# Will this change to a Trainium2 kernel pass its check?

The kernel runs 4 model parts in a row (falcon, t5enc, olmo, t5dec) on the 8 cores of one Trainium2 chip. It is written with Tile and Bass and kept as a source tree under src/, which a build step joins into one file. The check builds it, runs it in the instruction-level simulator with the race detector on, and compares the outputs with a reference. The source before the change passes.

## The change

~~~diff
--- a/src/common/constants.py
+++ b/src/common/constants.py
@@ -13,7 +13,7 @@
         self.nc, self.arena, self.at = nc, arena, TOP
         self.ident = self._tile("ident", [P, P], BF)
         self.identf = self._tile("identf", [P, P], F32)
-        self.minus_half = self._tile("minus_half", [P, 8], F32)
+        self.minus_half = self._tile("minus_half", [P, 2], F32)
         self.masks = self._tile("masks", [P, 4 * P], BF)
         self.zeros = self.masks[:, 0:P]
         self.causal = self.masks[:, 3 * P : 4 * P]
--- a/src/common/exchange.py
+++ b/src/common/exchange.py
@@ -34,10 +34,6 @@
     def covered(self, inst, name=None):
         reason = "the arrivals cover this core's own block"
         self.tc.declare_no_dep(inst.ins, group=self._key(name), reason=reason)
-        return inst
-    def unhindered(self, inst):
-        for signal in self.cc.barrier_signals:
-            self.tc.declare_no_dep(inst.ins, signal.name, reason="peers write behind a later send of this core")
         return inst
     def broadcast(self, name, dst, src, *, settle=None, **pattern):
         group = self._group(settle) if settle else None
--- a/src/common/handover.py
+++ b/src/common/handover.py
@@ -3,9 +3,8 @@
 from src.common.hw import CW
 from src.common.routes import share
 class Handed:
-    def __init__(self, tiles, own=None, arrival=None, sums=(), landings=()):
+    def __init__(self, tiles, own=None, arrival=None):
         self.tiles, self.own, self.arrival = [flat(t) for t in tiles], own, arrival
-        self.sums, self.landings = sums, landings
 def columns_to_all(ex, name, dst, src, settle=None):
     ex.gather(name, dst, src, settle=settle, **COLUMNS)
 def rows_to_all(ex, name, dst, src):
--- a/src/common/norms.py
+++ b/src/common/norms.py
@@ -18,8 +18,8 @@
     layer.nc.scalar.activation(out, sums, ACTF.Ln, scale=scale, bias=eps)
     layer.nc.scalar.activation(out, out, ACTF.Exp, scale=-0.5)
 def split_in_two(engine, out, x):
-    engine.tensor_copy(out[:, :, 0], x)
-    engine.tensor_tensor(out[:, :, 1], x, out[:, :, 0], ALU.subtract)
+    engine.tensor_copy(out[:, 0:1], x)
+    engine.tensor_tensor(out[:, 1:2], x, out[:, 0:1], ALU.subtract)
 def column_to_rows(layer, bank, summands, identity, out):
     for n, column in enumerate(summands):
         lhsT, last = column.broadcast_to([column.shape[0], P]), n == len(summands) - 1
--- a/src/common/program.py
+++ b/src/common/program.py
@@ -51,10 +51,8 @@
         return self.room.bank(key, shape, dtype, name)
     covers = False
     ex = None
-    def products(self, out, pairs, *, each=None, **how):
-        if self.covers and self.ex:
-            each = self.ex.covered
-        return products.accumulate(self, out, pairs, each=each, **how)
+    def products(self, out, pairs, **how):
+        return products.accumulate(self, out, pairs, each=self.ex.covered if self.covers and self.ex else None, **how)
     def project(self, out, w, x, columns=(0, 1), **how):
         for n, m in enumerate(columns):
             last = self.products(out[:, n, :], products.onto_columns(w, x, m), **how)
--- a/src/falcon/layer.py
+++ b/src/falcon/layer.py
@@ -6,7 +6,7 @@
 from src.falcon.attention import plan_attention, plan_exchange_mix
 from src.falcon.config import DC, NB, NS
 from src.falcon.constants import plan_constants, plan_zero_scores
-from src.falcon.mlp import plan_base, plan_down, plan_load_w_down, plan_load_w_up, plan_up
+from src.falcon.mlp import plan_down, plan_load_w_down, plan_load_w_up, plan_up
 from src.falcon.oproj import plan_ln2, plan_loads_o, plan_o_proj
 from src.falcon.output import handed, make_output_tiles, plan_output
 from src.falcon.plan import PLAN, SLOTS_DOWN, SLOTS_UP
@@ -52,20 +52,17 @@
         plan_load_w_down(self, 2, mixed, 1.8)
         plan_load_w_down(self, 3, self.up_read[3][0:1], 1.9)
         plan_load_w_down(self, 0, self.up_read[3][1:2], 2.0)
-        self.base = [plan_base(self, s, [*mixed, *self.h2_in]) for s in range(NS)]
         self.plan.run()
     def exchange_down(self):
         recv = (self.at("recv", [P, 3, DC], BF, f"recv{s}", plus=s * 3 * KB) for s in range(NS))
         self.recv = self.lands(*recv)
         make_output_tiles(self)
         return self.block(SLOTS_DOWN)
-    def down(self, beside):
-        self.down_steps, self.summed = Steps(self.tc, "down", SUMMED), {}
-        rest = [plan_down(self, s, plan_output) for s in range(NS)]
-        self.plan_last = rest.pop()
+    def down(self):
+        self.down_steps = Steps(self.tc, "down", SUMMED)
+        *rest, self.plan_last = [plan_down(self, s, plan_output) for s in range(NS)]
         for plan in rest:
             plan()
-        beside(self)
         self.plan.run()
         return handed(self)
     def finish(self):
--- a/src/falcon/mlp.py
+++ b/src/falcon/mlp.py
@@ -56,12 +56,11 @@
         )
     deps = [*k.hid_ready[s], *k.ready_down[i]]
     summed = k.op(f"{tag}.{i}.{lo}", {"pe": (mm_us(width, KF), section)}, deps, 50 + s, tag, opens=tag_of)
-    k.summed.setdefault((s, i), summed)
     a = k.op(f"{tag}.{i}.{lo}.copy", {"act": (act_us(width), lambda: None)}, [summed], 9, closes=[summed])
     landed = k.recv[s][:, i - 1, cut]
     plan = lambda rank: [(ALL_ENGINES if i == 1 else NEAR_ENGINES, part[:], [(rank ^ i, landed)])]
     send = lambda: k.ex.deliver(("part", s, i, lo), plan, [landed], settle="all")
-    b = k.send(f"{tag}.{i}.{lo}.send", send, [a], 8, 10.0)
+    b = k.send(f"{tag}.{i}.{lo}.send", send, [a], 8, 3.0)
     add = lambda: plus(k, rest[:, cut], rest[:, cut], landed)
     blocks = range(lo, lo + width, P)
     def plan_add():
@@ -80,14 +79,12 @@
     final = lambda: plus(k, k.own[s][:, cut], acc[:, :width], rest[:, cut])
     def plan_final():
         deps, ways = [prev, *(got[c] for c in range(lo, lo + width, P))], {"dve": (0.1 + dve_us(width), final)}
-        return k.op(f"{tag}.final{lo}", ways, deps, 5, tag, closes=[first], lag=1.0)
+        return k.op(f"{tag}.final{lo}", ways, deps, 5, tag, closes=[first])
     return plan_final
-def plan_base(k, s, after):
+def plan_down(k, s, output):
     rest = k.at("rest", [P, DC], F32, f"rest{s}", plus=s * 2 * KB)
     add = lambda: plus(k, rest[:], k.x2[s][:], k.b_down[:])
-    return rest, k.op(f"down{s}.base", {"dve": (0.6, add)}, [k.hid_ready[s][0], *after], 50 + s, f"down{s}")
-def plan_down(k, s, output):
-    rest, base = k.base[s]
+    base = k.op(f"down{s}.base", {"dve": (0.6, add)}, [k.hid_ready[s][0]], 50 + s, f"down{s}")
     got, adds, finals = {c: base for c in range(0, DC, P)}, [], []
     for n, (i, lo, width) in enumerate(down_order(s)):
         if i:
--- a/src/falcon/output.py
+++ b/src/falcon/output.py
@@ -1,60 +1,33 @@
-from src.common.arena import KB, flat
-from src.common.exchange import ROWS
+from src.common.arena import KB
 from src.common.handover import Handed, columns_to_all
-from src.common.hw import ACTF, BF, F32, P, tokens
-from src.common.planner import Later, mm_us
-from src.common.products import evacuate, transpose_blocks
+from src.common.hw import BF, P
 from src.common.routes import ALL_ENGINES, FAR_ENGINES, FAR_TWO_HOPS, NEAR_ENGINES
 from src.falcon.config import DC, HANDED, NS
 def make_output_tiles(k):
-    places = (("w_o", 0), ("w_o", 8 * KB), ("mix_in", 0), ("mix_in", 8 * KB))
-    tiles = [k.at(place, [P, 8, DC], BF, f"y{s}", plus=plus) for s, (place, plus) in enumerate(places)]
-    k.handed, k.rows = tiles[:HANDED], [k.tile(f"rows{s}", [P, 8, DC]) for s in range(HANDED)] + tiles[HANDED:]
-    k.own = [t[:, 0, :] for t in k.rows]
-    k.own_t = [k.at("own_t", [P, 4, P], BF, f"own_t{s}", plus=s * KB) for s in range(HANDED)]
-    k.sums_in = [k.at("sums_in", [8, P], F32, f"sums_in{s}", plus=s * KB // 2) for s in range(HANDED)]
-    k.sums_row = k.tile("sums_row", [1, HANDED, P], F32, place="ln2_xn")
-    k.lands(*k.handed, *k.rows, *k.sums_in)
+    places = [("w_o", 0), ("w_o", 8 * KB), ("mix_in", 0), ("mix_in", 8 * KB)]
+    tiles = (k.at(place, [P, 8, DC], BF, f"y{s}", plus=plus) for s, (place, plus) in zip(range(NS), places))
+    k.gathered = k.lands(*tiles)
+    k.own = [k.at("mix_src", [P, DC], BF, f"own{s}", plus=s * KB) for s in range(HANDED)]
+    k.own.append(k.gathered[HANDED][:, 0, :])
 def handed(k):
-    tiles = [k.handed[i // 2][:, 4 * (i % 2) : 4 * (i % 2) + 4, :] for i in range(2 * HANDED)]
-    return Handed(tiles, sums=k.sums_in, landings=k.handed)
-def plan_handed(k, s, ready):
-    tag, own_t = f"y{s}", k.own_t[s]
-    turned = Later(lambda: k.bank("pv", (P, 4, P), BF, name="y_t"))
-    summed = Later(lambda: k.bank("pv", (1, P), F32, name="y_ss"))
-    sq, row = k.at("squares", [P, 4, P], BF, f"squares{s}"), k.sums_row[:, s, :]
-    squares = lambda: k.nc.scalar.activation(out=sq[:], in_=turned[:], func=ACTF.Square)
-    def sums():
-        k.products(summed.open()[:], ((k.consts.ones[:, 0:1], sq[:, f, :]) for f in range(4)))
-    turn = lambda: transpose_blocks(k, turned.open(), [k.own[s][:, tokens(f)] for f in range(4)])
-    a = k.op(f"{tag}.turn", {"pe": (mm_us(P, 4), turn)}, [ready], 4, tag, opens="pv")
-    b = k.op(f"{tag}.copy", {"dve": (0.45, lambda: evacuate(k, "dve", own_t[:], turned[:]))}, [a], 4, tag)
-    c = k.op(f"{tag}.squares", {"act": (0.65, squares)}, [b], 4, tag, closes=[a], lag=2.0)
-    d = k.op(f"{tag}.sums", {"pe": (mm_us(P, 4), sums)}, [c], 4, tag, opens="pv")
-    e = k.op(f"{tag}.row", {"act": (0.3, lambda: evacuate(k, "act", row, summed[:]))}, [d], 4, tag, closes=[d])
-    send_x = lambda: columns_to_all(k.ex, tag, k.handed[s][:], flat(own_t), settle="y")
-    sent = k.send(f"{tag}.send", send_x, [b], 5, 6.0)
-    send_sums = lambda: k.ex.gather(f"sums{s}", k.sums_in[s][:], row, settle="y", **ROWS)
-    return k.send(f"{tag}.send_sums", send_sums, [e, sent], 5, 6.0)
+    return Handed([k.gathered[i // 2][:, 4 * (i % 2) : 4 * (i % 2) + 4, :] for i in range(2 * HANDED)])
 def plan_output(k, s, lo, width, ready):
-    cut, tile = slice(lo, lo + width), k.rows[s]
-    small = width <= P
-    near, far = (NEAR_ENGINES, FAR_TWO_HOPS) if small else (ALL_ENGINES, FAR_ENGINES)
-    lanes = [(), ALL_ENGINES, near, near, FAR_ENGINES, FAR_ENGINES, far, far]
-    pieces = [(slice(0, width), tile[:, 0, cut])]
-    group = "y" if s < HANDED else "all"
-    send = lambda: k.ex.to_rank0(("out", s, lo), tile[:, :, cut], pieces, ((1, 8),), lanes=lanes, settle=group)
+    cut, tile = slice(lo, lo + width), k.gathered[s]
+    if s < HANDED:
+        send = lambda: columns_to_all(k.ex, f"y{s}", tile[:], k.own[s][:], settle="y")
+    else:
+        small = width <= P
+        near, far = (NEAR_ENGINES, FAR_TWO_HOPS) if small else (ALL_ENGINES, FAR_ENGINES)
+        lanes = [(), ALL_ENGINES, near, near, FAR_ENGINES, FAR_ENGINES, far, far]
+        pieces = [(slice(0, width), tile[:, 0, cut])]
+        send = lambda: k.ex.to_rank0(("out", lo), tile[:, :, cut], pieces, ((1, 8),), lanes=lanes, settle="all")
     def store():
         for g in range(2):
             row = (2 * s + g) * P
             dst = k.out[row : row + P, :].rearrange("p (c n) -> p c n", c=4)[:, :, cut]
             k.store(dst, tile[:, 4 * g : 4 * g + 4, cut])
-    a = k.send(f"gather{s}.{lo}", send, [ready], 5.5, 4.0 if s == HANDED else 6.0)
-    if s < HANDED:
-        sent = plan_handed(k, s, ready)
-        if s == HANDED - 1:
-            k.settled = k.settle("settle_y", "y", sent, 8.0, 8.5)
-    stored = k.op(f"store{s}.{lo}", {"sp": (1.0, store)}, [a], 60, f"store{s}")
-    if s < HANDED:
-        k.stored = stored
+    a = k.send(f"gather{s}.{lo}", send, [ready], 5, 4.0 if s == HANDED else 6.0)
+    if s == HANDED - 1:
+        k.settle("settle_y", "y", a, 6.0, 8.5)
+    k.op(f"store{s}.{lo}", {"sp": (1.0, store)}, [a], 60, f"store{s}")
 
--- a/src/falcon/plan.py
+++ b/src/falcon/plan.py
@@ -1,5 +1,5 @@
 from src.common.arena import Plan
-from src.falcon.config import DC, HANDED, NS
+from src.falcon.config import DC, NS
 PLACES = dict(
     w_up0=0, w_up1=16,
     x_late=0,
@@ -11,13 +11,12 @@
     mix_src=88,
     x=92, xn=100, h=108, w_qkv=124, v=148, ka=153, qa=161, pt=169, mix=181, junk=182,
     w_up2=92, w_up3=108, w_down1=124, w_down2=140, recv=156, part=168, rest=181,
-    rows0=116, rows1=76, rows2=84, squares=180, own_t=201, sums_in=204,
 )
 SHELVES = ((189, 201),)
 RINGS = dict(acc=(0, 1), s0=(2,), s1=(7,), st=(3,), pv=(5, 6))
 PLAN = Plan(PLACES, SHELVES, RINGS)
 SLOTS_UP = 2 * 2 + 3 * NS + 2
-SLOTS_DOWN = 18 + 3 * HANDED + 2 + 2
+SLOTS_DOWN = 18 + 5 + 2
 def down_order(s):
     if s < NS - 1:
         return [(i, 0, DC) for i in (1, 2, 3, 0)]
--- a/src/olmo/layer.py
+++ b/src/olmo/layer.py
@@ -131,13 +131,13 @@
         store_late()
         early, late = range(0, 4), range(4, 8)
         gate_up_open(self, early)
-        gate_up(self, early, range(0, 4), slice(0, P))
+        gate_up(self, early, range(0, 2), slice(0, P))
         y_norm(self, 1)
         y_parts(self, 1)
-        gate_up(self, early, range(0, 4), slice(P, T))
+        gate_up(self, early, range(0, 2), slice(P, T))
         gate_up_open(self, late)
-        gate_up(self, late, range(0, 4))
-        gate_up(self, range(0, 8), range(4, 14))
+        gate_up(self, late, range(0, 2))
+        gate_up(self, range(0, 8), range(2, 14))
         load_next()
         self.nc.scalar.preload_act_table_set("silu_and_others")
         finish_hidden(self, range(14, KD))
@@ -174,6 +174,7 @@
         rows0 = self.tile("rows0", [P, CW])
         norm_and_add(self, 0, 0, rows0[:])
         rows_to_all(self.ex, "x", self.x_next, rows0[:])
+        load_more(self.ex.last_send)
         self.ex.settle("part")
         self.store(self.out[0:P, :], self.x_next)
         begin_next(1)
@@ -183,7 +184,6 @@
         fold_partials(self, fo)
         square_rows(self, fo[:], 1)
         norm_and_add(self, 1, 4, self.rows1[:, 0, :])
-        load_more(self.ex.arrived["x"])
         rows_to_rank0(self)
         return Handed([self.x_next], arrival=self.ex.arrived["x"])
 
--- a/src/olmo/plan.py
+++ b/src/olmo/plan.py
@@ -9,11 +9,11 @@
     "prob0": 20, "prob1": 21, "qh0": 23, "kh0": 23.5, "qh1": 24, "kh1": 24.5,
     "x2T": 20, **{f"hT{m}": 28 + m / 2 for m in range(FT)}, "yn0": 188, "yn1": 192,
     **{f"part{i}_{n}": 188 + 4 * i + n for i in range(NT) for n in range(4)},
-    "mix_all0": 32, "mix_all1": 36, "y_all0": 40, "y_all1": 91, "y_own0": 85.75, "y_own1": 86.28125, "ssq_all": 200,
+    "mix_all0": 32, "mix_all1": 36, "y_all0": 40, "y_all1": 44.125, "y_own0": 48.25, "y_own1": 48.78125, "ssq_all": 49.5,
     "xT": 58, **{f"{name}{i}": 66 + 4 * i + n for n, name in enumerate(TABLES) for i in range(NT)},
     "wd0": 58, "wd1": 66, "wd2": 148, "wd3": 196,
-    "grow": 44.0625, "gm8": 45.5625, "ang4": 46.0625, "comb": 47.0625, "rep8": 47.59375, "sel4": 47.84375,
-    "wo0": 87, "wo1": 81.75, "late": 96, "sums": 100,
+    "grow": 87, "gm8": 88.5, "ang4": 89, "comb": 90, "rep8": 90.53125, "sel4": 90.78125,
+    "wo0": 91, "wo1": 81.75, "late": 96, "sums": 100,
     **{f"w{name}{n}": at + 4 * j for n, at in enumerate((50, 124, 132, 140, 96, 104)) for j, name in enumerate("gu")},
     "wg6": 116, "wu6": 156,
 }
--- a/src/schedule.py
+++ b/src/schedule.py
@@ -25,7 +25,7 @@
         falcon.attention_and_up()
     t5enc.load_first()
     with falcon.exchange_down():
-        x = falcon.down(t5enc.beside)
+        x = falcon.down()
         with stage("t5enc.start"):
             t5enc.start(x, falcon.finish)
     with t5enc.exchange():
--- a/src/t5dec/plan.py
+++ b/src/t5dec/plan.py
@@ -11,7 +11,7 @@
     **{f"{name}{n}": 177.5 + 0.5 * (3 * n + i) for n in range(5) for i, name in enumerate(("gs", "gl", "us"))},
     **{f"mem{n}": 136 + 4 * n for n in range(OWN_TILES)}, "wg2": 136, "wu2": 141, "wg3": 146, "wu3": 151,
     **{f"wd{n}": 156 + 2.5 * n for n in range(4)},
-    "g_a_row": 144, "g_c_row": 84, "g_m_row": 84.5,
+    "g_a_row": 84, "g_c_row": 84, "g_m_row": 84.5,
     "mix1_all": 0, "u1_all": 4, "mix2_all": 8, "u2_all": 12, "outg": 16, "hid_all": 74,
     "kT": 28, "hT": 40, "v": 44,
 }
@@ -40,7 +40,7 @@
 def down(st, parts):
     return [weight(st, f"wd{n}", [P, 5, CW], "w_down", cut=slice(5 * n, 5 * n + 5)) for n in parts]
 def first_loads(st):
-    return memory(st, 0) + square(st, "wck") + memory(st, 1) + square(st, "wq") + row(st, "g_a", D)
+    return row(st, "g_a", D) + memory(st, 0) + square(st, "wck") + memory(st, 1) + square(st, "wq")
 def key_value_loads(st):
     return square(st, "wk") + square(st, "wv")
 def more_loads(st):
--- a/src/t5enc/attention.py
+++ b/src/t5enc/attention.py
@@ -42,5 +42,6 @@
     out = out.rearrange("p (b t) -> p b t", t=P)
     transpose_out(e, blocks_of(e.next_bank(), 2), out, blocks, ident=e.flip[:])
     e.spread("mix", i, mix_view(e, i), e.mixt[i % 2][:])
-    e.arrive("mix", i, [mix_view(e, i)])
+    if i != 1:
+        e.arrive("mix", i, [mix_view(e, i)])
 
--- a/src/t5enc/config.py
+++ b/src/t5enc/config.py
@@ -21,14 +21,14 @@
         "w_down": (None, ALL8),
     }
 START = """
-    U0 K0 K1 R0 E0 R1 E1 U1 K2 K3 R2 E2 R3 E3 U2 K4 K5 R4 E4 R5 E5 Y0 Q0 V0
+    T0 U0 T1 U1 K0 T2 R0 K1 E0 R1 U2 E1 T3 K2 R2 E2 U3 T4 K3 R3 U4 E3 T5 K4 R4 K5 E4 U5 R5 E5 Y0 Q0 V0
 """
 ATTENTION = """
     S0 Q2 S1 Q1 P0 V5 S2 V1 P1 V4 S3 V3 P2 S4 V2 P3 S5 A0 Q3 A1 N0 P4 M0 A2 P5 S6 Q4 S7 A3 N1
-    Q5 P6 M1 S8 A4 P7 A5 S9 N2 O0 P8 A6 X0 S10 A7 M2 N3 P9 S11
+    Q5 P6 M1 S8 A4 Y0 P7 A5 S9 N2 O0 P8 A6 X0 S10 H1 A7 M2 N3 P9 S11 O1
 """
 HAND_OVER = """
-    A8 M3 A9 N4 P10 O1 P11 X1 M4 A10 A11 F0.0 N5 O2 O3 M5
+    A8 M3 A9 N4 P10 Y3 P11 X1 M4 A10 A11 F0.0 N5 O2 O3 M5
 """
 FEED_FORWARD = """
     F0.1 X2 F0.2 F0.3 X3 O4 O5 X4 F0.4 X5 I0 Z0 G1 Z1 G2 Z2 G3 Z3 L0 D0 D1 W0 L1 G4 W1
--- a/src/t5enc/ffn.py
+++ b/src/t5enc/ffn.py
@@ -30,7 +30,7 @@
 def ffn_unit(e, i):
     banks, rb2, s = [e.next_bank() for _ in range(NF)], e.rb2[i % 2], e.ffn_steps
     done = {
-        s.at("products", NF): [e.w_g, e.w_u, e.x_tiles[i // 2]],
+        s.at("products", NF): [e.w_g, e.w_u, e.xy[i]],
         s.at("scaled", NF): [*banks, rb2],
         s.at("gated", NF): [],
         s.at("multiplied", NF): [*e.gu, *e.gl, e.hid[i % N_SEND]],
@@ -77,6 +77,6 @@
         return
     seen = [out_view(e, i)] + [hid_view(e, i)] * (i < HANDED)
     if i == 0:
-        seen += [mix_view(e, n) for n in range(NT)] + [t[:] for t in e.ssq]
+        seen += [mix_view(e, n) for n in range(NT)] + [t[:] for t in (*e.xy, *e.ssq)]
     let_sync_see(e, seen, one_by_one=True)
 
--- a/src/t5enc/layer.py
+++ b/src/t5enc/layer.py
@@ -1,22 +1,24 @@
-from src.common.arena import Ring, flat
-from src.common.constants import mark, zero_one
+from src.common.arena import Ring, view
+from src.common.constants import zero_one
 from src.common.exchange import COLUMNS
 from src.common.handover import Handed, own_columns
-from src.common.hw import ALU, CW, P, tokens
+from src.common.hw import CW, F32, KD, P, tokens
 from src.common.order import let_sync_see, run
+from src.common.products import keep_warm
 from src.common.program import Layer
 from src.common.sections import GATED, Steps
+from src.common.softmax import exponents
 from src.t5enc.attention import attend, normalize, scores, send_mix, softmax, transpose_p
 from src.t5enc.config import (
     ATTENTION, DH, FEED_FORWARD, HANDED, HAND_OVER, LATE, LATE_ROWS, NF, NT, START,
 )
 from src.t5enc.ffn import down, ffn_unit, ffn_up, send_hid, send_out, store_out
-from src.t5enc.oproj import ffn_columns, ffn_row, ffn_stats, project_o, send_xy
+from src.t5enc.oproj import ffn_columns, ffn_row, ffn_stats, project_o, residual_t, send_xy
 from src.t5enc.plan import (
     O_BANK, PLAN, PT_BANKS, RINGS, SCRATCH, SLOTS, S_BANKS, ZONE, attention_tiles, bias_loads, down_loads,
-    LATE_HID, exchange_tiles, first_tiles, gain_loads, hid_view, mix_view, out_view, qkv_loads, up_loads, xy_view,
+    LATE_HID, exchange_tiles, first_tiles, gain_loads, hid_view, mix_view, out_view, qkv_loads, up_loads,
 )
-from src.t5enc.qkv import plan_gains, project_qk, project_v, row_broadcast, row_stats
+from src.t5enc.qkv import first_k, project_qk, project_v, row_broadcast, row_stats, scale_qk, transpose_x
 class Encoder(Layer):
     def __init__(self, program, ins, out):
         super().__init__(program, ins, out, PLAN)
@@ -33,20 +35,13 @@
         with self.nc.allow_non_contiguous_dma(reason="256 gains, 2 per partition"):
             self.stream(gain_loads(self), together=True, name="t5enc_gains")
         self.stream(qkv_loads(self), name="t5enc_qkv")
-        self.consts.make_late()
-        self.nc.gpsimd.memset(self.of_die[:], 1.0)
-        for base, step in ((0, 1), (3, -1)):
-            mark(self, self.of_die[:], base=base, pattern=[[-4 * step, 2]], step=step, value=0.0, compare=ALU.is_ge)
-    def beside(self, k):
-        plan_gains(self, k)
-        load = lambda: self.stream(bias_loads(self), name="t5enc_bias")
-        k.op("t5enc.bias", {"sp": (5.0, load)}, [k.stored, k.settled], 59)
     def start(self, x, finish):
-        self.xt, self.sums = [t.rearrange("p (k t) -> p k t", t=P) for t in x.tiles], x.sums
-        attention_tiles(self, x.landings)
+        self.x = x.tiles
+        attention_tiles(self)
         self.use_banks("start")
         self._constants()
-        self.nc.scalar.preload_act_table_set("natural_log_exp_and_others")
+        exponents(self, self.junk[:, 0:1], self.consts.ident[:, 0:1])
+        self.stream(bias_loads(self), name="t5enc_bias")
         run(START, self._start_steps(finish))
         self.stream(up_loads(self), name="t5enc_up")
         exchange_tiles(self)
@@ -54,7 +49,7 @@
     def exchange(self):
         self.lands(*(mix_view(self, i) for i in range(2)))
         self.lands(self.zone[:, ZONE // 2 - 16 :], self.scratch[:, SCRATCH // 2 - 16 :])
-        self.lands(*self.x_tiles, *self.ssq, self.own_rows)
+        self.lands(*self.xy, *self.ssq, self.own_rows)
         return self.block(SLOTS)
     def attention(self):
         self.pt_bank, self.o_bank = [self.bank(n) for n in PT_BANKS], self.bank(O_BANK)
@@ -88,23 +83,36 @@
             store_out(self, i)
     def _constants(self):
         nc = self.nc
+        self.consts.make_late()
         for col in self.ssqcol:
             nc.vector.memset(col[:], 0.0)
         nc.vector.memset(self.v[:, :, :, DH : DH + 1], 1.0)
+        nc.vector.tensor_copy(self.g_af[:], self.g_a[:])
     def _late_constants(self):
         nc = self.nc
         for i in range(NT):
-            own_columns(self, "gpsimd", self.xres[:, :, tokens(i)], flat(self.xt[i]))
+            own_columns(self, "gpsimd", self.xs[:, i, :], self.x[i])
         for ssq in self.ssq:
             nc.gpsimd.memset(ssq[:], 0.0)
         zero_one(self, self.flip, base=1 - P, pattern=[[1, P]], step=1)
     def _start_steps(self, finish):
-        evacs = []
+        evacs, first = [], []
+        def project_k(i):
+            if i == 0:
+                first.extend(self.next_bank() for _ in range(2))
+                first_k(self, first, 0, KD // 2)
+            elif i == 1:
+                first_k(self, first, KD // 2, KD)
+                evacs.extend(lambda n=n, bank=bank: scale_qk(self, 1, n, bank) for n, bank in enumerate(first))
+            else:
+                evacs.append(project_qk(self, 1, i))
         return {
             "Y": lambda _: finish(),
-            "U": lambda n: row_stats(self, n),
+            "B": lambda n: keep_warm(self, view(self.next_bank(), 0, [4, P], F32), n),
+            "T": lambda i: transpose_x(self, i),
+            "U": lambda i: row_stats(self, i),
             "R": lambda i: row_broadcast(self, self.split[:, 2 * i : 2 * i + 2], self.rb[:, tokens(i)]),
-            "K": lambda i: evacs.append(project_qk(self, 1, i)),
+            "K": project_k,
             "E": lambda i: evacs.pop(0)(),
             "Q": lambda i: project_qk(self, 0, i)(),
             "V": lambda b: project_v(self, b)(),
@@ -119,6 +127,8 @@
             "A": lambda u: attend(self, u),
             "N": lambda i: normalize(self, i),
             "M": lambda i: send_mix(self, i),
+            "H": lambda i: self.arrive("mix", i, [mix_view(self, i)], hold=True),
+            "Y": lambda i: residual_t(self, i),
             "V": lambda b: project_v(self, b)(),
             "Q": lambda i: project_qk(self, 0, i)(),
             "O": lambda i: project_o(self, i),
@@ -147,7 +157,7 @@
             if i + 1 < NT:
                 ffn_stats(self, i + 1)
             if i == 2:
-                self.arrive("xy", NT - 1, [xy_view(self, NT - 1)], hold=True)
+                self.arrive("xy", NT - 1, [self.xy[NT - 1]], hold=True)
         def dn(i):
             down(self, i, 0, CW)
             send_out(self, i, 0, CW)
--- a/src/t5enc/oproj.py
+++ b/src/t5enc/oproj.py
@@ -1,8 +1,14 @@
 from src.common.hw import ACTF, ALU, P, tokens
-from src.common.products import evacuate, plus
+from src.common.products import evacuate, plus, transpose_blocks
 from src.t5enc.config import NT
 from src.t5enc.plan import N_XY, SSQ_GROUPS, mix_view, slots, ssq_group, ssq_view, xy_view
-from src.t5enc.qkv import row_broadcast, rstd_of, two_halves
+from src.t5enc.qkv import blocks_of, row_broadcast, rstd_of, two_halves
+def residual_t(e, i):
+    view = blocks_of(e.next_bank(), 6)
+    blocks = [e.xs[:, i + k, tokens(m)] for m in range(2) for k in range(3)]
+    transpose_blocks(e, view, blocks)
+    out = e.xres[:, :, i * P : (i + 3) * P].rearrange("p m (k t) -> p m k t", t=P)
+    e.nc.vector.tensor_copy(out, view.rearrange("p (m k) t -> p m k t", m=2))
 def project_o(e, i):
     nc, bank = e.nc, e.next_bank()
     e.project(two_halves(bank), e.w_o, slots(mix_view(e, i)))
@@ -16,7 +22,7 @@
     nc = e.nc
     e.spread("xy", i, xy_view(e, i), e.xyp[i % N_XY][:])
     if i < NT - 1:
-        e.arrive("xy", i, [xy_view(e, i)])
+        e.arrive("xy", i, [e.xy[i]])
     sq, bank = e.sq[i % N_XY], e.next_bank()
     e.products(bank[:, 0:1], ((sq[:, tokens(m)], e.consts.ones[:, 0:1]) for m in range(2)))
     n = ssq_group(i)
--- a/src/t5enc/plan.py
+++ b/src/t5enc/plan.py
@@ -1,7 +1,7 @@
 from concourse import bass
 from src.common.arena import KB, Plan, flat, view
-from src.common.hw import CW, F32, KD, P
-from src.common.stream import Load, by_tile, in_cuts
+from src.common.hw import CW, D, F32, KD, P
+from src.common.stream import Load, by_partition, by_tile, in_cuts
 from src.t5enc.config import DH, FC, HANDED, HEADS, NB, NF, NT, STRIP, T
 N_SN, N_PB, N_PT = 2, 4, 8
 N_XY = 3
@@ -10,14 +10,14 @@
 SSQ_GROUPS = ((0,), (1,), (2, 3), (4, 5))
 N_OUT = 4
 PLACES = {
+    **{f"xy{i}": 32 + 4 * i for i in range(NT)},
     "w_k": 92, "w_q": 100, "w_v": 108, "w_d": 96, "ssq_in0": 92, "ssq_in1": 92.5, "ssq_in2": 93, "ssq_in3": 94,
     "zone": 116, "late_zone": 140.03125, "scratch": 164,
-    "w_u": 0, "kt": 20, "qt": 23, "rb": 26, "w_g": 56,
+    "w_u": 0, "kt": 20, "qt": 23, "rb": 26, "xs": 29, "w_g": 56,
     **{f"bias{h}": 76 + 2.75 * h for h in range(HEADS)},
-    "mixq0": 87, "mixq1": 87.5, "mixt0": 88, "mixt1": 88.5,
+    "junk": 87, "mixq0": 87, "mixq1": 87.5, "mixt0": 88, "mixt1": 88.5,
     "xyp0": 89, "xyp1": 89.5, "xyp2": 90, "sq0": 90.5, "sq1": 91, "sq2": 91.5,
     "w_o": 188, "v": 196, "xres": 199.0625, "own_rows": 204.5,
-    "g_af": 200.59375, "of_die": 200.65625, "g_rows": 200.6875, "g_m": 205.5,
     **{f"hid{n}": 76 + 1.25 * n for n in range(N_SEND)}, **{f"outp{n}": 79.75 + 0.5 * n for n in range(N_OUT)},
     **{f"gu{n}": 81.75 + 0.5 * n for n in range(N_GU)}, **{f"gl{n}": 83.25 + 0.25 * n for n in range(N_GU)},
     **{f"rb2_{n}": 84 + 0.5 * n for n in range(2)}, **{f"sst{n}": 95 + 0.5 * n for n in range(2)},
@@ -40,7 +40,7 @@
     zone, at = (e.late_zone, HID * i) if i < 2 else (e.zone, 4 * KB * (i - 2))
     return view(zone, at, [8, 2 * P])
 def xy_view(e, i):
-    return view(flat(e.x_tiles[i // 2]), 4 * KB * (i % 2), [8, CW])
+    return e.xy[i][:].rearrange("p (r c) -> p r c", r=8)
 def hid_view(e, i):
     return view(e.zone if i // 2 % 2 else e.late_zone, HID * (i % 2), [8, NF * P])
 def out_view(e, i):
@@ -53,24 +53,24 @@
     return view[:, :, SSQ_GROUPS[n].index(i), :]
 def first_tiles(e):
     e.w_qkv = e.tiles(("w_q", "w_k", "w_v"), [P, KD, CW])
-    e.tile("g_rows", [KD, P])
+    e.tile("g_a", [P, KD])
     e.tile("g_m", [P, 2])
-    e.tile("g_af", [P, KD], F32)
-    e.tile("of_die", [8, 2], F32)
-def attention_tiles(e, x_tiles):
+def attention_tiles(e):
     e.make(dict(zone=[ZONE // 2], late_zone=[LATE_ZONE // 2], scratch=[SCRATCH // 2]))
-    e.x_tiles, e.xyraw = x_tiles, view(e.late_zone, XYRAW_O, [2, T])
+    e.xt, e.xyraw = view(e.zone, 0, [KD, T]), view(e.late_zone, XYRAW_O, [2, T])
+    e.bias = e.numbered("bias", HEADS, [P, STRIP])
     e.make(dict(
-        qt=[2, T], kt=[2, T], v=[NT, HEADS, DH + 1], xres=[2, T], w_o=[KD, CW], w_g=[KD, FC],
+        junk=[D], xs=[NT, CW], qt=[2, T], kt=[2, T], v=[NT, HEADS, DH + 1], xres=[2, T], w_o=[KD, CW], w_g=[KD, FC],
         w_u=[KD, FC], flip=[P], split=[2 * NT], split2=[2 * NT],
     ))
     e.make(dict(
-        rb=[T], rstd=[NT], ssq2=[8 * NT], rstd2=[NT], nmax=[2 * 2 * NT],
+        rb=[T], g_af=[KD], ssx=[NT], rstd=[NT], ssq2=[8 * NT], rstd2=[NT], nmax=[2 * 2 * NT],
         rinv=[NT * HEADS],
     ), F32)
     e.ssqcol = e.numbered("ssqcol", 2, [P, 32])
     e.ssqrow = [e.tile(f"ssqrow{n}", [P, 32 * len(group)]) for n, group in enumerate(SSQ_GROUPS)]
 def exchange_tiles(e):
+    e.xy = e.numbered("xy", NT, [P, 16 * P])
     e.ssq = [e.tile(f"ssq_in{n}", [P, 8 * 32 * len(group)]) for n, group in enumerate(SSQ_GROUPS)]
     e.mixq, e.mixt = e.numbered("mixq", 2, [P, CW]), e.numbered("mixt", 2, [P, 2 * P])
     e.xyp, e.sq = e.numbered("xyp", N_XY, [P, 2 * P]), e.numbered("sq", N_XY, [P, 2 * P])
@@ -82,12 +82,11 @@
     e.tile("own_rows", [P, HANDED, CW])
 def gain_loads(e):
     columns = e.ins["g_m"][:].rearrange("(m p) -> p m", p=P)
-    return [Load(e.g_rows, e.ins["g_a"][:].rearrange("(k p) -> k p", p=P)), Load(e.g_m, columns)]
+    return [Load(e.g_a, e.ins["g_a"][:].rearrange("(p j) -> p j", p=P)), Load(e.g_m, columns)]
 def qkv_loads(e):
-    w = [Load(t, by_tile(e.ins[m][:, :])) for t, m in zip(e.w_qkv, ("w_q", "w_k", "w_v"))]
+    w = [Load(t, by_partition(e.ins[m][:, :])) for t, m in zip(e.w_qkv, ("w_q", "w_k", "w_v"))]
     return [w[1], w[0], w[2]]
 def bias_loads(e):
-    e.bias = e.numbered("bias", HEADS, [P, STRIP])
     return [Load(e.bias[h], bass.AP(e.ins["pos_bias"], h * NB, [[1, P], [1, STRIP]])) for h in range(HEADS)]
 def up_loads(e):
     src = e.ins["w_o"][:, :].rearrange("(r p j) n -> p r j n", p=P, j=2)
--- a/src/t5enc/qkv.py
+++ b/src/t5enc/qkv.py
@@ -1,35 +1,23 @@
 from concourse import bass
 from src.common.arena import view
-from src.common.hw import ALU, BF, CW, D, F32, KD, P, tokens
-from src.common.norms import column_to_rows, inv_sqrt, inv_sqrt_on_act, split_in_two, sums_over_ranks
-from src.common.planner import Later
-from src.common.products import evacuate, onto_tokens, times_rows
+from src.common.hw import ALU, CW, D, F32, KD, P, tokens
+from src.common.norms import column_to_rows, inv_sqrt, split_in_two, square_sums
+from src.common.products import evacuate, onto_columns, onto_tokens, times_rows, transpose_gained
 from src.t5enc.config import DH, EPS, HEADS
 def two_halves(bank):
     return view(bank, 0, [2, P], bank.dtype)
 def blocks_of(bank, n=8):
     return view(bank, 0, [n, P])
-def plan_gains(e, k):
-    turned = Later(lambda: k.bank("pv", (P, KD), BF, name="t5enc_gains"))
-    turn = lambda: e.nc.tensor.transpose(turned.open()[:], e.g_rows[:], e.consts.ident[:KD, :KD])
-    a = k.op("t5enc.turn_gains", {"pe": (0.1, turn)}, [k.summed[0, 2]], 5, opens="pv")
-    copy = lambda: e.nc.vector.tensor_copy(e.g_af[:], turned[:])
-    b = k.op("t5enc.gains", {"dve": (0.1, copy)}, [a], 5, closes=[a])
-    for w, after in zip((e.w_qkv[1], e.w_qkv[0], e.w_qkv[2]), (k.summed[1, 2], k.summed[2, 1], k.summed[2, 3])):
-        for n in range(KD):
-            part, gain = w[:, n, :], e.g_af[:, n : n + 1]
-            scale = lambda part=part, gain=gain: evacuate(e, "act", part, part, gain=gain)
-            k.op(f"t5enc.gain{n}", {"act": (0.4, scale)}, [b, after], 70, "t5enc.gains")
-def summands(split):
-    return split.rearrange("p (i n) -> p i n", n=2)
-def rstd_of(e, ssq, rstd, split):
+def transpose_x(e, i):
+    banks, out = [blocks_of(e.next_bank()) for _ in range(2)], e.xt[:, :, tokens(i)]
+    transpose_gained(e, banks, out, e.x[i], e.g_a, e.g_af, acts=4 if i < 2 else 2)
+def rstd_of(e, ssq, rstd, split=None):
     inv_sqrt(e, rstd, ssq, 1.0 / D, EPS, engine=e.nc.gpsimd)
-    split_in_two(e.nc.gpsimd, summands(split), rstd)
-def row_stats(e, n):
-    bank, cols = e.next_bank(), slice(2 * n, 2 * n + 2)
-    sums_over_ranks(e, bank[:, 0:2], e.sums[n][:], e.of_die[:])
-    inv_sqrt_on_act(e, e.rstd[:, cols], bank[:, 0:2], 1.0 / D, EPS)
-    split_in_two(e.nc.vector, summands(e.split[:, 4 * n : 4 * n + 4]), e.rstd[:, cols])
+    if split is not None:
+        split_in_two(e.nc.gpsimd, split, rstd)
+def row_stats(e, i):
+    square_sums(e, e.ssx[:, i : i + 1], e.x[i], e.junk[:])
+    rstd_of(e, e.ssx[:, i : i + 1], e.rstd[:, i : i + 1], e.split[:, 2 * i : 2 * i + 2])
 def row_broadcast(e, split, out_row):
     summands = [split[:, n : n + 1] for n in range(2)]
     column_to_rows(e, e.next_bank()[:, 0:P], summands, e.consts.ident[:], out_row)
@@ -38,7 +26,7 @@
     return bass.AP(ap.tensor, ap.offset + (n - 1) * step, [*outer, [-step, n]])
 def project_qk(e, which, i):
     bank = e.next_bank()
-    e.project(two_halves(bank), e.w_qkv[which], e.xt[i], each=e.ex and e.ex.unhindered)
+    e.project(two_halves(bank), e.w_qkv[which], e.xt[:, :, tokens(i)])
     return lambda: scale_qk(e, which, i, bank)
 def scale_qk(e, which, i, bank):
     out, ps = (e.qt, e.kt)[which][:, :, tokens(i)], two_halves(bank)
@@ -47,9 +35,16 @@
         e.nc.vector.scalar_tensor_tensor(out, backwards(ps), 0.125, backwards(rb), ALU.mult, ALU.mult)
     else:
         times_rows(e, out, ps, e.rb[:, tokens(i)])
+def first_k(e, banks, lo, hi):
+    for k0 in range(lo, hi, 4):
+        for i, bank in enumerate(banks):
+            for m in range(2):
+                pairs = onto_columns(e.w_qkv[1], e.xt[:, :, tokens(i)], m, range(k0, k0 + 4))
+                first, last = k0 == 0 and m == 0, k0 + 4 == KD and m == 1
+                e.products(bank[:, tokens(m)], pairs, first=first, last=last, skip_group_check=True)
 def project_v(e, b):
     bank = e.next_bank()
-    e.products(bank[:, 0:CW], onto_tokens(e.xt[b], e.w_qkv[2]), each=e.ex and e.ex.unhindered)
+    e.products(bank[:, 0:CW], onto_tokens(e.xt[:, :, tokens(b)], e.w_qkv[2]))
     heads = view(bank, 0, [HEADS, DH], F32)
     return lambda: evacuate(e, "dve", e.v[:, b, :, 0:DH], heads, gain=e.rstd[:, b : b + 1])
 
~~~

## Review

The diff adds xt in zone for t5enc's input transposes and moves falcon's staged own rows to other addresses. This look, which starts from the diff's hunks in src/t5enc/plan.py, asks at which offsets xs, junk, xy0 to xy5, zone, bias and own_rows lie, how large each is, and which neighbours they meet.

~~~text
$ cat -n src/t5enc/plan.py | sed -n '1,80p'
1	from concourse import bass
2	from src.common.arena import KB, Plan, flat, view
3	from src.common.hw import CW, F32, KD, P
4	from src.common.stream import Load, by_tile, in_cuts
5	from src.t5enc.config import DH, FC, HANDED, HEADS, NB, NF, NT, STRIP, T
6	N_SN, N_PB, N_PT = 2, 4, 8
7	N_XY = 3
8	N_GU = 3
9	N_SEND = 3
10	SSQ_GROUPS = ((0,), (1,), (2, 3), (4, 5))
11	N_OUT = 4
12	PLACES = {
13	    "w_k": 92, "w_q": 100, "w_v": 108, "w_d": 96, "ssq_in0": 92, "ssq_in1": 92.5, "ssq_in2": 93, "ssq_in3": 94,
14	    "zone": 116, "late_zone": 140.03125, "scratch": 164,
15	    "w_u": 0, "kt": 20, "qt": 23, "rb": 26, "w_g": 56,
16	    **{f"bias{h}": 76 + 2.75 * h for h in range(HEADS)},
17	    "mixq0": 87, "mixq1": 87.5, "mixt0": 88, "mixt1": 88.5,
18	    "xyp0": 89, "xyp1": 89.5, "xyp2": 90, "sq0": 90.5, "sq1": 91, "sq2": 91.5,
19	    "w_o": 188, "v": 196, "xres": 199.0625, "own_rows": 204.5,
20	    "g_af": 200.59375, "of_die": 200.65625, "g_rows": 200.6875, "g_m": 205.5,
21	    **{f"hid{n}": 76 + 1.25 * n for n in range(N_SEND)}, **{f"outp{n}": 79.75 + 0.5 * n for n in range(N_OUT)},
22	    **{f"gu{n}": 81.75 + 0.5 * n for n in range(N_GU)}, **{f"gl{n}": 83.25 + 0.25 * n for n in range(N_GU)},
23	    **{f"rb2_{n}": 84 + 0.5 * n for n in range(2)}, **{f"sst{n}": 95 + 0.5 * n for n in range(2)},
24	}
25	SHELVES = ((202.0625, 204.5),)
26	PLAN = Plan(PLACES, SHELVES)
27	RINGS = dict(start=(3, 4, 5, 6, 0, 1), attention=(3,), hand_over=(4, 5, 6, 7, 3), feed_forward=range(8))
28	PT_BANKS, O_BANK, S_BANKS = (0, 1), 2, (4, 6)
29	ZONE, LATE_ZONE, HID, XYRAW_O = 24 * KB + 32, 23 * KB, 10 * KB, 20 * KB
30	SN_O = OUT_O = 0
31	PB_O = SN_O + N_SN * T * 4
32	PT_O = PB_O + N_PB * T * 2
33	SCRATCH = PT_O + N_PT * T * 2
34	LATE_HID = (NT - 2, NT - 1)
35	LATE_SLOTS = len(LATE_HID) + NT - HANDED + 3
36	SLOTS = 3 * NT - len(LATE_HID) + len(SSQ_GROUPS) + 2 * HANDED + 2
37	def slots(landed):
38	    return flat(landed).rearrange("p (k t) -> p k t", t=P)
39	def mix_view(e, i):
40	    zone, at = (e.late_zone, HID * i) if i < 2 else (e.zone, 4 * KB * (i - 2))
41	    return view(zone, at, [8, 2 * P])
42	def xy_view(e, i):
43	    return view(flat(e.x_tiles[i // 2]), 4 * KB * (i % 2), [8, CW])
44	def hid_view(e, i):
45	    return view(e.zone if i // 2 % 2 else e.late_zone, HID * (i % 2), [8, NF * P])
46	def out_view(e, i):
47	    return view(e.scratch, OUT_O + 4096 * i, [8, CW])
48	def ssq_group(i):
49	    return next(n for n, group in enumerate(SSQ_GROUPS) if i in group)
50	def ssq_view(e, i):
51	    n = ssq_group(i)
52	    view = e.ssq[n][:].rearrange("p (r k c) -> p r k c", r=8, c=32)
53	    return view[:, :, SSQ_GROUPS[n].index(i), :]
54	def first_tiles(e):
55	    e.w_qkv = e.tiles(("w_q", "w_k", "w_v"), [P, KD, CW])
56	    e.tile("g_rows", [KD, P])
57	    e.tile("g_m", [P, 2])
58	    e.tile("g_af", [P, KD], F32)
59	    e.tile("of_die", [8, 2], F32)
60	def attention_tiles(e, x_tiles):
61	    e.make(dict(zone=[ZONE // 2], late_zone=[LATE_ZONE // 2], scratch=[SCRATCH // 2]))
62	    e.x_tiles, e.xyraw = x_tiles, view(e.late_zone, XYRAW_O, [2, T])
63	    e.make(dict(
64	        qt=[2, T], kt=[2, T], v=[NT, HEADS, DH + 1], xres=[2, T], w_o=[KD, CW], w_g=[KD, FC],
65	        w_u=[KD, FC], flip=[P], split=[2 * NT], split2=[2 * NT],
66	    ))
67	    e.make(dict(
68	        rb=[T], rstd=[NT], ssq2=[8 * NT], rstd2=[NT], nmax=[2 * 2 * NT],
69	        rinv=[NT * HEADS],
70	    ), F32)
71	    e.ssqcol = e.numbered("ssqcol", 2, [P, 32])
72	    e.ssqrow = [e.tile(f"ssqrow{n}", [P, 32 * len(group)]) for n, group in enumerate(SSQ_GROUPS)]
73	def exchange_tiles(e):
74	    e.ssq = [e.tile(f"ssq_in{n}", [P, 8 * 32 * len(group)]) for n, group in enumerate(SSQ_GROUPS)]
75	    e.mixq, e.mixt = e.numbered("mixq", 2, [P, CW]), e.numbered("mixt", 2, [P, 2 * P])
76	    e.xyp, e.sq = e.numbered("xyp", N_XY, [P, 2 * P]), e.numbered("sq", N_XY, [P, 2 * P])
77	    e.tile("w_d", [P, 8 * NF, CW])
78	    e.gu, e.gl = e.numbered("gu", N_GU, [P, 2 * P]), e.numbered("gl", N_GU, [P, P])
79	    e.rb2 = e.numbered("rb2_", 2, [P, P], F32)
80	    e.hid, e.outp = e.numbered("hid", N_SEND, [P, NF * P]), e.numbered("outp", N_OUT, [P, CW])
~~~

Those lines put zone at 116 KB, late_zone at 140.03125 KB and mix views 2 to 5 in zone, where the change would place xt; xs and junk have only the diff's offsets, 29 and 87 KB. This look asks where split_in_two, minus_half, transpose_gained, square_sums, last_send, hold, unhindered and the table preloads occur, and where keep_warm, by_partition and exponents are defined.

~~~text
$ grep -rnE 'split_in_two|minus_half|transpose_gained|square_sums|last_send|hold\b|unhindered|def keep_warm|def by_partition|def exponents|def own_columns|preload_act|def onto_columns|rstd_of\(|inv_sqrt\(' src
src/common/products.py:11:def onto_columns(w, x, m, ks=range(KD)):
src/common/products.py:18:def keep_warm(layer, bank, n):
src/common/products.py:22:def keep_warm_in(layer, bank, n):
src/common/products.py:68:def transpose_gained(layer, banks, out, x, gains, columns=None, acts=0):
src/common/handover.py:15:def own_columns(layer, engine, dst, tile):
src/common/stream.py:8:def by_partition(src):
src/common/constants.py:16:        self.minus_half = self._tile("minus_half", [P, 8], F32)
src/common/constants.py:28:        self.nc.gpsimd.memset(self.minus_half[:], -0.5)
src/common/exchange.py:38:    def unhindered(self, inst):
src/common/exchange.py:95:    def last_send(self):
src/common/exchange.py:97:    def arrive(self, name, tiles, *, rank=None, hold=False):
src/common/exchange.py:102:        marker = self.cc.wait_inc(self.slot(name), count, acquire=[t[:] for t in tiles], block_collective=hold)
src/common/program.py:64:    def keep_warm(self, n, bank):
src/common/softmax.py:14:def exponents(layer, out, scores, *, scale=1.0, bias=0.0, sums=None):
src/common/norms.py:4:def square_sums(layer, out, x, junk):
src/common/norms.py:10:def power_minus_half(layer, out, x):
src/common/norms.py:12:    return layer.nc.gpsimd.tensor_tensor(out, x, layer.consts.minus_half[0:rows, 0:n], ALU.pow)
src/common/norms.py:13:def inv_sqrt(layer, out, sums, scale, eps, *, tmp=None, engine=None):
src/common/norms.py:16:    return power_minus_half(layer, out, tmp)
src/common/norms.py:20:def split_in_two(engine, out, x):
src/t5dec/self_attention.py:4:from src.common.norms import column_to_rows, inv_sqrt_on_act, square_sums
src/t5dec/self_attention.py:5:from src.common.products import evacuate, onto_tokens, times_rows, transpose_gained
src/t5dec/self_attention.py:17:    square_sums(st, ssq[:], st.x, flat(st.v))
src/t5dec/self_attention.py:21:    transpose_gained(st, banks, st.tile("hT", [P, KD, T]), st.x, st.g_a)
src/t5dec/layer.py:15:from src.t5dec.project import gained, project_residual, residual_by_token, send_square_sums
src/t5dec/layer.py:41:        self.stream(loads, behind=self.ex.last_send, desc=BUSY, name="t5dec_up")
src/t5dec/layer.py:66:        send_square_sums(self, "o", sq, 4, "q1", self.rows1)
src/t5dec/layer.py:74:        send_square_sums(self, "co", sq, 5, "q2", self.rows2)
src/t5dec/project.py:25:def send_square_sums(st, name, sq, bank, to, rows):
src/t5dec/project.py:33:    inv_sqrt(st, rs[:], ps[:], 1.0 / D, EPS, tmp=ms[:])
src/t5dec/cross_attention.py:20:    inv_sqrt(st, rs[:], ps[:], 1.0 / D, EPS, tmp=ms[:])
src/olmo/layer.py:53:        self.nc.scalar.preload_act_table_set("natural_log_exp_and_others")
src/olmo/layer.py:142:        self.nc.scalar.preload_act_table_set("silu_and_others")
src/olmo/layer.py:146:        self.ex.arrive("yown", self.y_own, hold=True)
src/olmo/layer.py:148:        self.nc.scalar.preload_act_table_set("natural_log_exp_and_others")
src/olmo/layer.py:156:        load_more(self.ex.last_send)
src/olmo/final.py:3:from src.common.norms import inv_sqrt_on_act, square_sums
src/olmo/final.py:36:    square_sums(s, st[:, 0:1], y, s.tile("junk", [P, CW])[:])
src/olmo/attention.py:32:def exponents(s, i, h):
src/olmo/qkv.py:2:from src.common.norms import send_sums, square_sums
(58 lines in all)
~~~

That listing stopped at 40 of 58 lines; it showed norms.py line 12 slicing minus_half to n columns, and transpose_gained at products.py line 68 with a columns argument. Hazard one is a caller of inv_sqrt wider than two columns, which the cut minus_half would not cover. This look asks which callers remain and what shapes ms and rs have.

~~~text
$ grep -rnE 'inv_sqrt\(|power_minus_half\(|split_in_two|rstd_of\(|\b(ms|rs|rstd|rstd2|ssq2|ps)\b.*(tile|bank)|g_a_row|g_c_row|"g_[acm]"' src
src/common/products.py:70:    for half, ps in enumerate(banks):
src/common/norms.py:10:def power_minus_half(layer, out, x):
src/common/norms.py:13:def inv_sqrt(layer, out, sums, scale, eps, *, tmp=None, engine=None):
src/common/norms.py:16:    return power_minus_half(layer, out, tmp)
src/common/norms.py:20:def split_in_two(engine, out, x):
src/t5dec/self_attention.py:10:    ps = st.bank(bank, shape, name=f"{name}_ps")
src/t5dec/self_attention.py:23:    rs, scale = (st.tile(name, [P, 1], F32) for name in ("rs1", "scale1"))
src/t5dec/self_attention.py:26:    ps = st.bank(bank, [P, T], name="rsb1_ps")
src/t5dec/self_attention.py:27:    column_to_rows(st, ps[:], [rs[:]], st.consts.identf[:], st.tile("rsb1", [P, T], F32)[:])
src/t5dec/self_attention.py:29:    cols, ps = st.xs[:].rearrange("t (q m) -> t m q", m=2), st.bank(5, [P, 2, T], BF, "xsps")
src/t5dec/self_attention.py:30:    st.transpose(ps, st.tile("xsT", [P, 2, T]), [cols[:, m, :] for m in range(2)])
src/t5dec/self_attention.py:32:    ps, w = st.bank(bank, [P, 2, T], name=f"{name}ps"), st.t[w]
src/t5dec/self_attention.py:40:    ps = st.bank(bank, [P, CW], name="vsps")
src/t5dec/self_attention.py:51:    ps = st.bank(bank, [P, T], name="ss_rps")
src/t5dec/config.py:28:        "g_c": (ALL8,),
src/t5dec/config.py:29:        "g_m": (ALL8,),
src/t5dec/layer.py:32:            gains(self, "g_a", [P, KD], "o (p k) -> o k p", 5)
src/t5dec/project.py:15:    ps = [st.bank(banks[m], [P, T], name=f"{name}_ps{m}") for m in range(2)]
src/t5dec/project.py:26:    ps = st.bank(bank, [1, T], name=f"{name}_qps")
src/t5dec/project.py:28:    send_sums(st, to, ps, st.tile(f"{name}_row", [1, T], F32), rows)
src/t5dec/project.py:30:    ps = st.bank(bank, [T, 1], name=f"{name}_tps")
src/t5dec/project.py:32:    rs, ms = st.tile(name, [T, 1], F32), st.tile(f"{name}_ms", [T, 1], F32)
src/t5dec/project.py:33:    inv_sqrt(st, rs[:], ps[:], 1.0 / D, EPS, tmp=ms[:])
src/t5dec/project.py:39:        ps = st.bank(banks[m], [P, P], name=f"x2ps{m}")
src/t5dec/plan.py:14:    "g_a_row": 144, "g_c_row": 84, "g_m_row": 84.5,
src/t5dec/plan.py:43:    return memory(st, 0) + square(st, "wck") + memory(st, 1) + square(st, "wq") + row(st, "g_a", D)
src/t5dec/plan.py:47:    loads = memory(st, 2) + row(st, "g_c", CW) + row(st, "g_m", CW) + square(st, "wcv")
src/t5dec/memory.py:10:        ps, cut = st.bank(6 + part, [P, 8, P], BF, f"mps{n}{part}"), range(8 * part, 8 * part + 8)
src/t5dec/memory.py:20:    ps = st.bank("units", [P, 2, P], name=f"kps{j}")
src/t5dec/memory.py:35:    gains(st, "g_c", [P, 2], "o (q k) -> o k q", 5)
src/t5dec/memory.py:36:    gains(st, "g_m", [P, 2], "o (q k) -> o k q", 4)
src/t5dec/ffn.py:40:    ps, rsb = st.bank(1, [P, T], name="rsb3_ps"), st.tile("rsb3", [P, T], F32)
src/t5dec/ffn.py:57:    ps = [st.bank(h, [P, P], name=f"dps{h}") for h in range(2)]
src/t5dec/cross_attention.py:10:    ps = st.bank(bank, [P, 2, HALF], name=f"qcps{a}")
src/t5dec/cross_attention.py:14:    ps, ones = st.bank(bank, [P, 2], name="rs2_tps"), st.consts.ones8[0:N_CORES, :]
src/t5dec/cross_attention.py:19:    rs, ms = st.tile("rs2", [P, 2], F32), st.tile("rs2_ms", [P, 2], F32)
src/t5dec/cross_attention.py:20:    inv_sqrt(st, rs[:], ps[:], 1.0 / D, EPS, tmp=ms[:])
src/t5dec/cross_attention.py:25:    ps, q = [st.bank(banks[par], [P, S], name=f"cs{a}{par}") for par in range(2)], st.t[f"qcT{a}"]
src/t5dec/cross_attention.py:45:    ps = cross_scores(st, a, banks)
src/t5dec/cross_attention.py:51:    ps = st.bank(bank, [P, 8, P], BF, f"cs_pps{a}{par}")
(81 lines in all)
~~~

Those lines, cut at 40 of 81, gave one column in src/t5dec/project.py and two in cross_attention.py, both inside a minus_half of 2; falcon, olmo and t5enc were not reached. They also showed t5dec's g_a gains at layer.py line 32 and g_c at memory.py line 35. This look asks which other calls and which stream orders exist.

~~~text
$ grep -rnE '[^_]inv_sqrt\(|split_in_two\(|rstd_of\(|load_more\(|mix_src|first_loads\(|more_loads\(|self\.settled|load_first\(|gate_up\(|products\(.*each=' src
src/schedule.py:26:    t5enc.load_first()
src/common/program.py:54:    def products(self, out, pairs, *, each=None, **how):
src/common/norms.py:13:def inv_sqrt(layer, out, sums, scale, eps, *, tmp=None, engine=None):
src/common/norms.py:20:def split_in_two(engine, out, x):
src/t5dec/layer.py:21:    def load_first(self):
src/t5dec/layer.py:22:        self.stream(first_loads(self), desc=BUSY, name="t5dec_first")
src/t5dec/layer.py:23:    def load_more(self, behind):
src/t5dec/layer.py:26:        self.stream(more_loads(self), behind=behind, desc=BUSY, name="t5dec_more")
src/t5dec/layer.py:40:        loads = gate_up(self, 0) + gate_up(self, 1) + square(self, "wco")
src/t5dec/layer.py:47:        loads = gate_up(self, 2) + gate_up(self, 3) + down(self, DOWN_AHEAD)
src/t5dec/project.py:33:    inv_sqrt(st, rs[:], ps[:], 1.0 / D, EPS, tmp=ms[:])
src/t5dec/plan.py:36:def gate_up(st, n):
src/t5dec/plan.py:42:def first_loads(st):
src/t5dec/plan.py:46:def more_loads(st):
src/t5dec/cross_attention.py:20:    inv_sqrt(st, rs[:], ps[:], 1.0 / D, EPS, tmp=ms[:])
src/olmo/layer.py:134:        gate_up(self, early, range(0, 4), slice(0, P))
src/olmo/layer.py:137:        gate_up(self, early, range(0, 4), slice(P, T))
src/olmo/layer.py:139:        gate_up(self, late, range(0, 4))
src/olmo/layer.py:140:        gate_up(self, range(0, 8), range(4, 14))
src/olmo/layer.py:156:        load_more(self.ex.last_send)
src/olmo/layer.py:186:        load_more(self.ex.arrived["x"])
src/olmo/ffn.py:11:def gate_up(s, ms, ks, cols=slice(0, T)):
src/falcon/layer.py:36:        mix_src = [self.at("mix_src", [P, 2, 2, P], BF, f"mix_src{s}", plus=s * KB) for s in range(NS)]
src/falcon/layer.py:37:        mixed = [plan_attention(self, j, mix_src[j // 2]) for j in range(NB)]
src/falcon/layer.py:38:        sent = [plan_exchange_mix(self, s, mix_src[s], mixed[2 * s : 2 * s + 2]) for s in range(NS)]
src/falcon/plan.py:11:    mix_src=88,
src/falcon/attention.py:64:def plan_attention(k, j, mix_src):
src/falcon/attention.py:104:            evacuate(k, engine, mix_src[:, j % 2, f, :], turned()[:, f, :], bias=k.vec("b_v", f))
src/falcon/attention.py:108:def plan_exchange_mix(k, s, mix_src, deps):
src/falcon/attention.py:113:        return [(engines, mix_src[:, block], [(to, place(to)) for to in cores]) for engines, block, cores in lanes]
src/t5enc/layer.py:31:    def load_first(self):
src/t5enc/qkv.py:25:def rstd_of(e, ssq, rstd, split):
src/t5enc/qkv.py:26:    inv_sqrt(e, rstd, ssq, 1.0 / D, EPS, engine=e.nc.gpsimd)
src/t5enc/qkv.py:27:    split_in_two(e.nc.gpsimd, summands(split), rstd)
src/t5enc/qkv.py:32:    split_in_two(e.nc.vector, summands(e.split[:, 4 * n : 4 * n + 4]), e.rstd[:, cols])
src/t5enc/qkv.py:52:    e.products(bank[:, 0:CW], onto_tokens(e.xt[b], e.w_qkv[2]), each=e.ex and e.ex.unhindered)
src/t5enc/oproj.py:40:    rstd_of(e, part, e.rstd2[:, i : i + 1], e.split2[:, 2 * i : 2 * i + 2])
~~~

Those lines close hazard one: the calls of inv_sqrt left are one column in oproj.py line 40, one and two in t5dec, and the diff's single column in row_stats. Still open are g_a_row and g_c_row sharing 84 KB, xt under late mix landings, own tiles under junk, and olmo's moved load. Following the schedule hunk, this look asks in which order stages, loads and exchanges are emitted.

~~~text
$ cat -n src/schedule.py | sed -n '8,60p'
8	from src.t5enc.layer import Encoder
9	from src.t5enc.plan import LATE_SLOTS
10	LAYERS = {
11	    "falcon": (Falcon, spec_falcon),
12	    "t5enc": (Encoder, spec_t5enc),
13	    "olmo": (Olmo, spec_olmo),
14	    "t5dec": (Decoder, spec_t5dec),
15	}
16	def shard_spec():
17	    return {f"{name}_{k}": v for name, (_, spec) in LAYERS.items() for k, v in spec().items()}
18	def make_layers(program, ins, outs):
19	    for (name, (layer, _)), out in zip(LAYERS.items(), outs):
20	        yield layer(program, {k.removeprefix(name + "_"): v for k, v in ins.items() if k.startswith(name + "_")}, out)
21	def run(program, ins, outs):
22	    falcon, t5enc, olmo, t5dec = make_layers(program, ins, outs)
23	    stage = program.nc.named_scope
24	    with falcon.exchange_up():
25	        falcon.attention_and_up()
26	    t5enc.load_first()
27	    with falcon.exchange_down():
28	        x = falcon.down(t5enc.beside)
29	        with stage("t5enc.start"):
30	            t5enc.start(x, falcon.finish)
31	    with t5enc.exchange():
32	        with stage("t5enc.attention"):
33	            t5enc.attention()
34	        with stage("t5enc.feed_forward"):
35	            x = t5enc.feed_forward(*olmo.early())
36	    with olmo.exchange(t5enc.late_landings(), LATE_SLOTS):
37	        with stage("t5enc.late"):
38	            t5enc.late(olmo.ex)
39	        with stage("olmo.qkv"):
40	            olmo.qkv(x)
41	        with stage("olmo.attention"):
42	            olmo.attention(t5enc.late_rows)
43	        with stage("olmo.output_projection"):
44	            olmo.output_projection(t5enc.late_rows)
45	        with stage("olmo.hidden"):
46	            olmo.hidden(store_late=t5enc.store_late_rows, load_next=t5dec.load_first)
47	        with stage("olmo.down_product"):
48	            olmo.down_product(load_more=t5dec.load_more)
49	        with stage("olmo.final_rows"):
50	            x = olmo.final_rows(begin_next=t5dec.begin, load_more=t5dec.load_rest)
51	    with t5dec.exchange():
52	        with stage("t5dec.self_attention"):
53	            t5dec.self_attention(x)
54	        with stage("t5dec.cross_attention"):
55	            x2 = t5dec.cross_attention()
56	        with stage("t5dec.feed_forward"):
57	            t5dec.feed_forward(x2)
~~~

The greps placed t5dec's call of first_loads at layer.py line 22, that of more_loads at line 26 and the g_a gains at line 32. This look asks whether the g_c and g_m rows are streamed before or after the gains that read g_a, since the change puts g_a_row, which is D wide, on the bytes of g_c_row and g_m_row.

~~~text
$ cat -n src/t5dec/layer.py | sed -n '17,62p'
17	class Decoder(Layer):
18	    covers = True
19	    def __init__(self, program, ins, out):
20	        super().__init__(program, ins, out, PLAN)
21	    def load_first(self):
22	        self.stream(first_loads(self), desc=BUSY, name="t5dec_first")
23	    def load_more(self, behind):
24	        self.stream(key_value_loads(self), behind=behind, desc=BUSY, name="t5dec_kv")
25	    def load_rest(self, behind):
26	        self.stream(more_loads(self), behind=behind, desc=BUSY, name="t5dec_more")
27	    def begin(self, part):
28	        if part == 0:
29	            attention_tiles(self)
30	        memory_units(self, UNITS_A[part])
31	        if part == 1:
32	            gains(self, "g_a", [P, KD], "o (p k) -> o k p", 5)
33	    def exchange(self):
34	        landing_tiles(self)
35	        return self.block(SLOTS)
36	    def self_attention(self, x):
37	        [self.x] = x.tiles
38	        own_columns(self, "vector", self.xs[:], self.x)
39	        self_attention(self, WARM_K, WARM_S, WARM_V)
40	        loads = gate_up(self, 0) + gate_up(self, 1) + square(self, "wco")
41	        self.stream(loads, behind=self.ex.last_send, desc=BUSY, name="t5dec_up")
42	        memory_units(self, UNITS_B)
43	        share_tiles(self)
44	        self._project_self()
45	    def cross_attention(self):
46	        self.ex.settle("shared")
47	        loads = gate_up(self, 2) + gate_up(self, 3) + down(self, DOWN_AHEAD)
48	        self.stream(loads, behind=self.ex.arrived["q1"], desc=FREE, name="t5dec_up2")
49	        cross_attention(self)
50	        self.keep_warm(WARM_MIX2, 3)
51	        x2n, copied = self._project_cross()
52	        self.stream(down(self, DOWN_BEHIND), behind=copied, desc=FREE, name="t5dec_down")
53	        self.keep_warm(WARM_U2, 3)
54	        return x2n
55	    def feed_forward(self, x2n):
56	        hidden_tiles(self)
57	        output(self, x2n)
58	    def _project_self(self):
59	        def send(m, u):
60	            if m == 1:
61	                gather_slots(self.ex, "u1", self.u1_all, u)
62	        x0g = gained(self, "x0g", self.xsT, self.g_c)
~~~

Those lines emit the g_a gains inside begin, in part 1, at line 32, and load_rest streams more_loads, whose g_c and g_m rows the earlier grep showed; the olmo hunk puts load_more before begin_next(1). This look asks how row and more_loads make their tiles, where they lie, and whether g_c_row falls on the bytes of g_a_row.

~~~text
$ cat -n src/t5dec/plan.py | sed -n '4,60p'
4	from src.t5dec.config import FL, HALF, KF, OWN_TILES, RT, S, T
5	PLACES = {
6	    "wq": 104, "wk": 112, "wv": 120, "wck": 128,
7	    "wg0": 104, "wu0": 109, "wg1": 114, "wu1": 119, **{f"cs_p{n}": 124 + 2 * n for n in range(4)},
8	    "cs_pT0": 132, "cs_pT1": 134,
9	    "wcv": 20, "wo": 87, "wcq": 58, "wco": 66, "wd4": 87, "wd5": 89.5, "cs_pT2": 60, "cs_pT3": 62,
10	    **{f"memT{n}": 172 + 4 * n for n in range(RT)}, "wd6": 172, "wd7": 174.5,
11	    **{f"{name}{n}": 177.5 + 0.5 * (3 * n + i) for n in range(5) for i, name in enumerate(("gs", "gl", "us"))},
12	    **{f"mem{n}": 136 + 4 * n for n in range(OWN_TILES)}, "wg2": 136, "wu2": 141, "wg3": 146, "wu3": 151,
13	    **{f"wd{n}": 156 + 2.5 * n for n in range(4)},
14	    "g_a_row": 144, "g_c_row": 84, "g_m_row": 84.5,
15	    "mix1_all": 0, "u1_all": 4, "mix2_all": 8, "u2_all": 12, "outg": 16, "hid_all": 74,
16	    "kT": 28, "hT": 40, "v": 44,
17	}
18	SHELVES = ((48, 58), (166, 172), (96, 104))
19	PLAN = Plan(PLACES, SHELVES, dict(units=(1, 0)))
20	SLOTS = 3 + 4 + 1 + 5 + 4 + 1 + 2
21	def landing_tiles(st):
22	    slots = [KD, T]
23	    st.make(dict(mix1_all=slots, u1_all=slots, u2_all=slots, mix2_all=[2, KD, HALF], hid_all=[KF, T]))
24	    st.tiles(("rows1", "rows2"), [N_CORES, T], F32)
25	    st.arriving = st.lands(st.mix1_all, st.u1_all, st.u2_all, st.mix2_all, st.hid_all, st.rows1, st.rows2)
26	    st.lands(*st.memT[OWN_TILES:], st.tile("outg", [P, N_CORES, CW]))
27	def attention_tiles(st):
28	    st.memT = st.numbered("memT", RT, [P, KD, P])
29	    st.make(dict(xs=[CW], kT=[2, S], v=[RT, CW]))
30	def row(st, name, n):
31	    return [as_row(st.tile(f"{name}_row", [1, n]), st.ins[name][:])]
32	def square(st, name):
33	    return [weight(st, name, [P, KD, CW], name[0] + "_" + name[1:])]
34	def memory(st, n):
35	    return [Load(st.tile(f"mem{n}", [P, D]), st.ins["mem"][P * n : P * n + P, :])]
36	def gate_up(st, n):
37	    cut = slice(4 * n, 4 * n + 4)
38	    parts = (("wg", "w_gate"), ("wu", "w_up"))
39	    return [weight(st, f"{t}{n}", [P, 4, FL], src, cut=cut) for t, src in parts]
40	def down(st, parts):
41	    return [weight(st, f"wd{n}", [P, 5, CW], "w_down", cut=slice(5 * n, 5 * n + 5)) for n in parts]
42	def first_loads(st):
43	    return memory(st, 0) + square(st, "wck") + memory(st, 1) + square(st, "wq") + row(st, "g_a", D)
44	def key_value_loads(st):
45	    return square(st, "wk") + square(st, "wv")
46	def more_loads(st):
47	    loads = memory(st, 2) + row(st, "g_c", CW) + row(st, "g_m", CW) + square(st, "wcv")
48	    return loads + memory(st, 3) + square(st, "wo") + square(st, "wcq")
~~~

The schedule lines bind load_more in final_rows to t5dec.load_rest and begin_next to t5dec.begin. This look asks, around the olmo hunk, which of begin_next(0), begin_next(1) and load_more is emitted first today, and what stands between them.

~~~text
$ cat -n src/olmo/layer.py | sed -n '150,190p'
150	        self.part = [self.tiles([f"part{i}_{n}" for n in range(4)], [P, 512]) for i in range(NT)]
151	        down_late_last(self, 0, (0, 1, 2), (0, 1, 2))
152	        for n in range(4):
153	            if n == 3:
154	                down(self, 0, n, (n,))
155	            send_partials(self, 0, n, "part0")
156	        load_more(self.ex.last_send)
157	        self.ex.arrive("part0", [self.part_all0])
158	        for n in range(2):
159	            down(self, 1, n, (5 + n,))
160	            send_partials(self, 1, n, "part1")
161	        down(self, 1, 2, (7, 2))
162	        send_partials(self, 1, 2, "part1")
163	        self.ex.arrive("part1", self.part_all1[:3])
164	        sums = add_partials(self)
165	        for part in range(2):
166	            down(self, 1, 3, (5, 3), part)
167	            send_partials(self, 1, 3, "part13", slice(part * CW, (part + 1) * CW))
168	        square_rows(self, sums, 0)
169	        self.ex.arrive("part13", self.part_all1[3:])
170	    def final_rows(self, begin_next, load_more):
171	        begin_next(0)
172	        own_sums(self, 0, 4)
173	        own_rows(self, 0)
174	        rows0 = self.tile("rows0", [P, CW])
175	        norm_and_add(self, 0, 0, rows0[:])
176	        rows_to_all(self.ex, "x", self.x_next, rows0[:])
177	        self.ex.settle("part")
178	        self.store(self.out[0:P, :], self.x_next)
179	        begin_next(1)
180	        own_sums(self, 1, 2)
181	        own_rows(self, 1)
182	        fo = self.bank(3, [P, CW], F32, "fo")
183	        fold_partials(self, fo)
184	        square_rows(self, fo[:], 1)
185	        norm_and_add(self, 1, 4, self.rows1[:, 0, :])
186	        load_more(self.ex.arrived["x"])
187	        rows_to_rank0(self)
188	        return Handed([self.x_next], arrival=self.ex.arrived["x"])
~~~

Whether an early overwrite of g_a_row stalls, is refused or is read as another tensor may depend on what the arena does with a tile whose bytes a new tile takes. This look asks in src/common/arena.py, imported at the top of both plan files, what happens to an older tile when a later one overlaps it.

~~~text
$ cat -n src/common/arena.py | sed -n '1,80p'
1	from src.common.hw import BF, F32, P, size_of, width
2	KB = 1024
3	SBUF_BYTES = 212_832
4	CONST_BYTES = 2_112
5	TOP = SBUF_BYTES - CONST_BYTES
6	BANKS, BANK_BYTES = 8, 2048
7	LINE = 32
8	def at_kb(kb):
9	    at = int(kb * KB)
10	    assert at == kb * KB and at % LINE == 0, kb
11	    return at
12	def lines(size):
13	    return -(-size // LINE) * LINE
14	class Arena:
15	    def __init__(self, sbuf, psum):
16	        self.sbuf, self.psum, self.rooms = sbuf, psum, []
17	    def tile(self, name, shape, dtype, at, limit=TOP):
18	        size = width(shape, dtype)
19	        assert 0 <= at and at + size <= limit, f"{name}: {at} + {size} is beyond {limit}"
20	        return self.sbuf.tile(list(shape), dtype, name=name, offset=at)
21	    def bank(self, index, shape=(P, 512), dtype=F32, name="bank"):
22	        assert 0 <= index and index * BANK_BYTES + width(shape, dtype) <= BANKS * BANK_BYTES, (name, index)
23	        return self.psum.tile(list(shape), dtype, name=name, offset=index * BANK_BYTES)
24	    def close(self):
25	        for room in self.rooms:
26	            stale = room.places.keys() - room.taken
27	            assert not stale, f"places that nobody took: {sorted(stale)}"
28	class Ring:
29	    def __init__(self, members):
30	        self.members, self.turn = list(members), -1
31	    def next(self):
32	        self.turn = (self.turn + 1) % len(self.members)
33	        return self.members[self.turn]
34	class Plan:
35	    def __init__(self, places, shelves=(), rings=None):
36	        self.places, self.shelves, self.rings = places, shelves, rings or {}
37	        for lo, hi in shelves:
38	            assert at_kb(lo) < at_kb(hi) <= TOP, (lo, hi)
39	class Room:
40	    def __init__(self, arena, plan):
41	        self.arena, self.plan, self.places = arena, plan, plan.places
42	        self.shelves = [[at_kb(lo), at_kb(hi)] for lo, hi in plan.shelves]
43	        self.rings = {name: Ring(banks) for name, banks in plan.rings.items()}
44	        self.shelved, self.turns, self.taken = {}, {}, set()
45	        arena.rooms.append(self)
46	    def _shelve(self, name, size):
47	        for shelf in self.shelves:
48	            if shelf[0] + size <= shelf[1]:
49	                shelf[0] += size
50	                return shelf[0] - size
51	        raise AssertionError(f"no shelf has {size} bytes for {name}: {self.shelves}")
52	    def tile(self, name, shape, dtype=BF, *, place=None, plus=0, bufs=1):
53	        size, key = lines(width(shape, dtype)), place or name
54	        self.taken.add(key)
55	        if key in self.places:
56	            at = at_kb(self.places[key]) + plus
57	            for lo, hi in self.plan.shelves:
58	                assert at + bufs * size <= at_kb(lo) or at >= at_kb(hi), f"{name} reaches into the shelf {lo}..{hi}"
59	        else:
60	            if key not in self.shelved:
61	                self.shelved[key] = self._shelve(key, bufs * size)
62	            at = self.shelved[key]
63	        if bufs > 1:
64	            at += self.turns.setdefault(key, Ring(range(bufs))).next() * size
65	        return self.arena.tile(name, shape, dtype, at)
66	    def bank(self, key, shape=(P, 512), dtype=F32, name=None):
67	        index = self.rings[key].next() if key in self.rings else key
68	        return self.arena.bank(index, shape, dtype, name or f"bank{index}")
69	def view(tile, offset, shape, dtype=BF):
70	    unit, size = size_of(tile.dtype), width([P, *shape], dtype)
71	    assert offset % unit == 0 and size % unit == 0, (offset, size)
72	    part = tile[:, offset // unit : (offset + size) // unit]
73	    if dtype != tile.dtype:
74	        part = part.bitcast(dtype)
75	    if len(shape) == 1:
76	        return part
77	    names = "abcd"[: len(shape)]
78	    return part.rearrange(f"p ({' '.join(names)}) -> p {' '.join(names)}", **dict(zip(names[1:], shape[1:])))
79	def flat(ap, keep=1):
80	    names = "abcdef"[: len(ap.shape)]
~~~

The diff and the t5dec plan lines put g_a_row at 84 KB, one row of D elements, meeting g_c_row, g_m_row at 84.5 and wo at 87, and the olmo hunk has final_rows create these before begin_next(1); in the arena lines, arena.tile passes a fixed offset and checks no overlap. This look asks, in src, how gains and as_row reach the row tile.

~~~text
$ grep -rnE '_row"\]|_row\b.*t\[|def gains|def as_row|UNITS_A|def memory_units|g_a\b|def transpose_rows|self\.t\[|self\.t =|\.sbuf\b|sbuf =' src
src/common/arena.py:16:        self.sbuf, self.psum, self.rooms = sbuf, psum, []
src/common/arena.py:20:        return self.sbuf.tile(list(shape), dtype, name=name, offset=at)
src/common/stream.py:17:def as_row(tile, src):
src/common/program.py:38:        self.t[name] = self.room.tile(name, shape, dtype, **where)
src/common/program.py:39:        return self.t[name]
src/t5dec/self_attention.py:8:def gains(st, name, shape, pattern, bank):
src/t5dec/self_attention.py:11:    cols = st.t[f"{name}_row"][:].rearrange(pattern, k=n)
src/t5dec/self_attention.py:21:    transpose_gained(st, banks, st.tile("hT", [P, KD, T]), st.x, st.g_a)
src/t5dec/config.py:31:UNITS_A = ("T0", "T1 K0 K1")
src/t5dec/layer.py:7:    DOWN_AHEAD, DOWN_BEHIND, T, UNITS_A, UNITS_B, UNITS_C, WARM_K, WARM_MIX2, WARM_S, WARM_U2, WARM_V, half,
src/t5dec/layer.py:30:        memory_units(self, UNITS_A[part])
src/t5dec/layer.py:32:            gains(self, "g_a", [P, KD], "o (p k) -> o k p", 5)
src/t5dec/plan.py:43:    return memory(st, 0) + square(st, "wck") + memory(st, 1) + square(st, "wq") + row(st, "g_a", D)
src/t5dec/memory.py:37:def memory_units(st, order):
src/falcon/constants.py:21:        return [Load(raw, src(name), raw[:, i, :]) for i, name in enumerate(("g_a", "b_a"))]
src/falcon/constants.py:24:    _put_vectors(k, ab, ("g_a", "b_a"), KD, c)
src/falcon/constants.py:30:        _put_vectors(k, own, ("g_a" + tag, "b_a" + tag), n, own_ready)
src/falcon/qkv.py:103:        return plan_turn(k, b, xn, normed, lambda d: h0[:, b, d, :], ("g_a", "b_a"), b + 0.5, ways)
src/falcon/qkv.py:114:        gains = ("g_a" + tag, "b_a" + tag)
src/t5enc/plan.py:85:    return [Load(e.g_rows, e.ins["g_a"][:].rearrange("(k p) -> k p", p=P)), Load(e.g_m, columns)]
~~~

gains at self_attention.py line 11 reads st.t of g_a_row, so the changed kernel emits that read after g_c_row, g_m_row and wo exist on the same bytes. What remains is how Tile treats two fixed-offset tiles that overlap when the older is still read later. This look asks which doc lines decide release, waiting and stale reads.

~~~text
$ grep -rnE 'overlap|[Ss]tale|now another|released? (tile|slot|when|by|at)|after (its )?release|offset=.*tile|last (use|access|read)' docs
(library or docs, not printed)
~~~

docs/trainium-docs/programming-models/02-tile.md, lines 48 to 61 in that listing, says hand-placed tiles may overlap and that Tile adds waits on the first write; what a later read of the older tile does was cut off. This look asks whether such a read is refused, waits for ever, or runs on replaced bytes.

~~~text
$ cat -n docs/trainium-docs/programming-models/02-tile.md | sed -n '44,100p'
(library or docs, not printed)
~~~

The Tile page answers that the first write of a tile placed by offset waits for the last use of whichever tiles were written there before it, that the compile deadlocks where one instruction reads one of two overlapping tiles and writes the other, and likewise where one tile, filled ahead of a loop, an If or a tc.block() that uses it, shares bytes with a second tile that gets its write inside. The g_c and g_m rows therefore likely wait for the g_a gains. Several closing lines in falcon and stream were not opened. What does the check on the changed kernel show?

## Verdict

1. The change has t5enc transpose x into xt inside zone, places xy at 32 to 56 KB, stages falcon's rows in mix_src, and moves t5dec's loads and g_a_row.
2. minus_half of two columns suffices: the printed inv_sqrt callers use one column or, in cross_attention.py line 20, two. Closed.
3. Peers write mix 2 to 5 into zone, where xt was read. H1, a holding arrival, precedes M2, and each core's M1 follows Q5 and the V steps in the diff's order. Likely ordered; the send code was not opened.
4. xt covers 116 to 140 KB, over w_down1 at 124. In the mlp.py hunk the part's products are planned immediately and its additions and finals later, so finish likely does not need w_down1. Whether the exchange block is a tc.block that pins w_down1 was not read. Open.
5. junk at 87 to 91 KB overlaps own at 88 to 91; these rows belong to sections planned before start, so Tile likely orders them.
6. The heaviest risk is g_a_row at 84 under g_c_row, g_m_row and wo, with load_more now before begin_next(1), whose gains read g_a_row. The Tile page makes the first write wait for that last use. T1, K0 and K1 likely use first_loads weights, so no cycle is apparent; the stream's issuing engine was not read. Open.
7. No open hazard was shown to fire; passing is likeliest.

Forecast: passes.

## The check

~~~text
tile_stack_falcon_t5_olmo_t5dec_b.py: 49 modules, 3313 lines
Relative error of output 0 in the simulator: 4.741e-03
Relative error of output 1 in the simulator: 6.352e-03
Relative error of output 2 in the simulator: 7.200e-03
Relative error of output 3 in the simulator: 8.178e-03
1 passed
~~~

## What the pass rests on

The run passed, and the review left the mix order around H1 closed only by the diff's step order. The first grep showed Exchange.arrive at src/common/exchange.py line 97 passing hold to wait_inc as block_collective. This look asks how sends, arrivals and a hold are written, to judge whether H1 alone keeps M2 off a peer's xt.

~~~text
$ cat -n src/common/exchange.py | sed -n '14,93p'
14	    def __init__(self, tc, cc, number):
15	        self.tc, self.nc, self.cc, self.number = tc, tc.nc, cc, number
16	        self._free, self._slots, self._groups, self._due = iter(cc.sems), {}, {}, {}
17	        self.arrived = {}
18	    def slot(self, name):
19	        if name not in self._slots:
20	            self._slots[name] = next(self._free)
21	        return self._slots[name]
22	    def share(self, name, other):
23	        self._slots[name] = self._slots[other]
24	    def _owe(self, name, counts):
25	        due = self._due.setdefault(name, [0] * N_CORES)
26	        for rank, count in counts:
27	            due[rank] += count
28	    def _group(self, name):
29	        if name not in self._groups:
30	            self._groups[name] = Group(self.slot(("settle", name)))
31	        return self._groups[name]
32	    def _key(self, name):
33	        return f"sent{self.number}" + ("" if name is None else f".{name}")
34	    def covered(self, inst, name=None):
35	        reason = "the arrivals cover this core's own block"
36	        self.tc.declare_no_dep(inst.ins, group=self._key(name), reason=reason)
37	        return inst
38	    def broadcast(self, name, dst, src, *, settle=None, **pattern):
39	        group = self._group(settle) if settle else None
40	        count = self.cc.remote_dma_broadcast_einops(
41	            dst, src, remote_sem=self.slot(name), local_sem=group and group.slot, **pattern
42	        )
43	        self._owe(name, [(rank, count) for rank in range(N_CORES)])
44	        for rank in range(N_CORES) if group else ():
45	            group.due[rank] += self.nc.gpsimd.remote_dma_broadcast_local_sem_inc
46	            group.sources[rank].append(src)
47	        for key in (self._key(None), self._key(name)):
48	            self.tc.add_to_no_dep_group(key, self.cc.last_trigger.ins)
49	    def gather(self, name, dst, src, *, settle=None, **pattern):
50	        self.broadcast(name, dst, src, settle=settle, **pattern)
51	        self.arrive(name, [dst])
52	    def _post(self, arm, name, moves, group):
53	        to = [[(*arm.to(rank, engines), dst) for rank, dst in dsts] for engines, _, dsts in moves]
54	        local = group and group.slot
55	        if len(moves) == 1 and len(to[0]) == 1:
56	            (engines, src, _), [[(pnc, rid, dst)]] = moves[0], to
57	            return self.cc.remote_dma(
58	                dst, src, remote_sem=self.slot(name), local_sem=local, pid=pnc, routing_id=rid,
59	                dma_engine_mask=mask_of(engines),
60	            )
61	        return self.cc.remote_dma_fused(
62	            [
63	                bass.RemoteDMATransfer(
64	                    dma_engine_mask=mask_of(engines), srcs=[src],
65	                    dsts=[bass.Dst(dst, rid=rid, pnc=pnc, write_sem=self.slot(name).sem) for pnc, rid, dst in dsts],
66	                )
67	                for (engines, src, _), dsts in zip(moves, to)
68	            ],
69	            local_sem=local,
70	        )
71	    def send(self, name, plan, *, settle=None, apart=False):
72	        group = self._group(settle) if settle else None
73	        plans = [plan(rank) for rank in range(N_CORES)]
74	        for rank, moves in enumerate(plans):
75	            used = [e for lane, _, _ in moves for e in lane]
76	            assert len(used) == len({*used}), (rank, used)
77	            for lane, src, dsts in moves:
78	                self._owe(name, [(to, len(lane)) for to, _ in dsts])
79	                if group:
80	                    group.due[rank] += len(lane)
81	                    group.sources[rank].append(src)
82	        for arm in arms(self.tc):
83	            if plans[arm.rank]:
84	                sent = self._post(arm, name, plans[arm.rank], group)
85	                if apart:
86	                    self.tc.declare_no_dep(sent.ins, group=self._key(None), reason="it shares no bytes with them")
87	    def deliver(self, name, plan, tiles, **how):
88	        self.send(name, plan, **how)
89	        self.arrive(name, tiles)
90	    @property
91	    def last_send(self):
92	        return self.cc.last_trigger
93	    def arrive(self, name, tiles, *, rank=None, hold=False):
~~~

The break depends on what wait_inc does with block_collective and acquire. This look asks where lib/concourse/tile.py documents block_collective, so that the effect of dropping the hold at H1 can be judged from its text.

~~~text
$ grep -rnE block_collective lib/concourse/tile.py
(library or docs, not printed)
~~~

exchange.py lines 38 to 46 show broadcast taking a slot per name and owing every rank, and lib/concourse/tile.py's matches from line 734 place wait_inc's contract between lines 734 and 806. This look asks which later accesses and sends wait for an arrival with and without the hold.

~~~text
$ cat -n lib/concourse/tile.py | sed -n '730,807p'
(library or docs, not printed)
~~~

The step table and Y, H and M live in src/t5enc/layer.py, as the diff's hunks showed, and the exchange's lands include the last 16 elements of zone. This look asks where H sits in the run steps now and which lines a patch would have to match.

~~~text
$ cat -n src/t5enc/layer.py | sed -n '44,123p'
44	        self.stream(bias_loads(self), name="t5enc_bias")
45	        run(START, self._start_steps(finish))
46	        self.stream(up_loads(self), name="t5enc_up")
47	        exchange_tiles(self)
48	        self._late_constants()
49	    def exchange(self):
50	        self.lands(*(mix_view(self, i) for i in range(2)))
51	        self.lands(self.zone[:, ZONE // 2 - 16 :], self.scratch[:, SCRATCH // 2 - 16 :])
52	        self.lands(*self.xy, *self.ssq, self.own_rows)
53	        return self.block(SLOTS)
54	    def attention(self):
55	        self.pt_bank, self.o_bank = [self.bank(n) for n in PT_BANKS], self.bank(O_BANK)
56	        self.use_banks("attention")
57	        self.s = [self.bank(n, (P, 1024)) for n in S_BANKS]
58	        run(ATTENTION, self._attention_steps())
59	    def feed_forward(self, *load_next):
60	        self.load_next, self.hid_ex = load_next, {}
61	        banks = [self.bank(n) for n in range(8)]
62	        self.pt_bank, self.o_bank = [banks[n] for n in PT_BANKS], banks[O_BANK]
63	        steps = self._attention_steps() | self._feed_forward_steps()
64	        self.use_banks("hand_over", banks)
65	        run(HAND_OVER, steps)
66	        self.use_banks("feed_forward", banks)
67	        run(FEED_FORWARD, steps)
68	        return Handed([out_view(self, i) for i in range(HANDED)], own=self.own_rows)
69	    def late_landings(self):
70	        return [*(hid_view(self, i) for i in LATE_HID), *(out_view(self, i) for i in range(HANDED, NT))]
71	    def late(self, ex):
72	        self.ex = ex
73	        run(LATE, self._feed_forward_steps())
74	    def late_rows(self, n, bank):
75	        i, lo, hi = LATE_ROWS[n]
76	        with self.nc.named_scope("t5enc.late_rows"):
77	            down(self, i, lo, hi, self.bank(bank))
78	            send_out(self, i, lo, hi)
79	        if n == len(LATE_ROWS) - 1:
80	            let_sync_see(self, [hid_view(self, i) for i in range(HANDED, NT)], one_by_one=True)
81	    def store_late_rows(self):
82	        for i in range(HANDED, NT):
83	            store_out(self, i)
84	    def _constants(self):
85	        nc = self.nc
86	        self.consts.make_late()
87	        for col in self.ssqcol:
88	            nc.vector.memset(col[:], 0.0)
89	        nc.vector.memset(self.v[:, :, :, DH : DH + 1], 1.0)
90	        nc.vector.tensor_copy(self.g_af[:], self.g_a[:])
91	    def _late_constants(self):
92	        nc = self.nc
93	        for i in range(NT):
94	            own_columns(self, "gpsimd", self.xs[:, i, :], self.x[i])
95	        for ssq in self.ssq:
96	            nc.gpsimd.memset(ssq[:], 0.0)
97	        zero_one(self, self.flip, base=1 - P, pattern=[[1, P]], step=1)
98	    def _start_steps(self, finish):
99	        evacs, first = [], []
100	        def project_k(i):
101	            if i == 0:
102	                first.extend(self.next_bank() for _ in range(2))
103	                first_k(self, first, 0, KD // 2)
104	            elif i == 1:
105	                first_k(self, first, KD // 2, KD)
106	                evacs.extend(lambda n=n, bank=bank: scale_qk(self, 1, n, bank) for n, bank in enumerate(first))
107	            else:
108	                evacs.append(project_qk(self, 1, i))
109	        return {
110	            "Y": lambda _: finish(),
111	            "B": lambda n: keep_warm(self, view(self.next_bank(), 0, [4, P], F32), n),
112	            "T": lambda i: transpose_x(self, i),
113	            "U": lambda i: row_stats(self, i),
114	            "R": lambda i: row_broadcast(self, self.split[:, 2 * i : 2 * i + 2], self.rb[:, tokens(i)]),
115	            "K": project_k,
116	            "E": lambda i: evacs.pop(0)(),
117	            "Q": lambda i: project_qk(self, 0, i)(),
118	            "V": lambda b: project_v(self, b)(),
119	        }
120	    def _attention_steps(self):
121	        def unit(u):
122	            scores(self, u)
123	            softmax(self, u)
~~~

The wait_inc text answers that, on one of a collective's own slots, a hold runs as a Pool wait, and the sends, signals and waits that come after it in the same collective are not issued until the count is reached; a plain marker executes nothing itself, and what waits for the arrivals includes later accesses by this core to the acquired buffers. The layer lines show barrier landings naming two late_zone views and zone's last 16 elements, not xt. Does the kernel still pass when H1 keeps its arrival but loses its hold?

The hold on H1, the arrival of mix 1, is what keeps a core from sending mix 2 into zone until each peer has sent its mix 1. Each peer sends mix 1 after Q4 and Q5, which read xt at zone's start, where mix 2 lands. Without it, O0, which stands before M2, reads mix 0, and mix 0 goes out before Q4 and Q5. The landing and a peer's reads of xt should then be unordered, and the race detector should report this.

~~~diff
--- a/src/t5enc/layer.py
+++ b/src/t5enc/layer.py
@@ -127,7 +127,7 @@
             "A": lambda u: attend(self, u),
             "N": lambda i: normalize(self, i),
             "M": lambda i: send_mix(self, i),
-            "H": lambda i: self.arrive("mix", i, [mix_view(self, i)], hold=True),
+            "H": lambda i: self.arrive("mix", i, [mix_view(self, i)]),
             "Y": lambda i: residual_t(self, i),
             "V": lambda b: project_v(self, b)(),
             "Q": lambda i: project_qk(self, 0, i)(),
~~~

The build succeeds and the run stops with a RaceCondition from the race detector, on zone, between a peer's mix 2 landing and the tensor engine's reads of xt in Q4 or Q5.

~~~text
tile_stack_falcon_t5_olmo_t5dec_b.py: 49 modules, 3313 lines
E   concourse.bass_interp.WorkerRaceCondition: Worker process crashed during simulation: 1 (exit code 1), 2 (exit code 1), 3 (exit code 1), 4 (exit code 1), 5 (exit code 1), 6 (exit code 1), 7 (exit code 1), 8 (exit code 1)
E   Worker 1 raised bass_rust.RaceCondition: Multi-core race on zone_12194: prior op issued by core 0, current op issued by core 5 (detected on core 0)
E   WRITE(zone_12194) without proper synchronization with prior op READ(zone_12194) which is core 0 PE instruction #5864, but this WRITE is only synchronized with core 0 PE instructions through #5772.
E   Prior Instruction I-14060 :  PE Matmult out=[dt.float32@bank3_13673_set+128:[[512, 128], [1, 128]]] in=[dt.bfloat16@zone_12194_set+1280:[[12304, 128], [1, 128]], dt.bfloat16@w_q_6697_set+384:[[4096, 128], [1, 128]]] start_tensor_calc=False stop_tensor_calc=False tile_size=(128, 128) tile_position=(0, 0) ldweights=False  layer=timed_kernel/t5enc.attention
E   Current Instruction I-14306 :  PL RemoteDMABroadcastHostgenTriggerAnt wait:S[DVE_88]>=298 out=[dt.bfloat16@zone_12194_set:[[12304, 128], [1, 2048]]] in=[dt.bfloat16@mixt0_13367_set:[[256, 128], [1, 256]]] contiguous_bytes=512 remote_sem=125 remote_sem_name=collective_4_88 local_sem_update=SyncUpdate(sync_type='semaphore', id=175, ant_name='DMAHOSTGEN3_88', update_mode='sem-add-imm', update_value=16, update_reg=None) src_stride_d=0 src_stride_i=262144 src_stride_j=0 dst_stride_s=512 dst_stride_i=262144 dst_stride_j=0 dim_i=128 dim_j=1 dst_shared=False cce=0 cce_dtype=0 replica_group_size=8 port_peer_only=False  layer=timed_kernel/t5enc.attention
E   Prior READ AP: PhysicalAccessPattern(ap=[[12304, 128], [1, 128]], offset=1280, dtype=dt.bfloat16, dynamic_ap_info=None, memref='zone_12194', memsetref='zone_12194_set', shape_register=None, bass_ap=None)
E   Current WRITE AP: PhysicalAccessPattern(ap=[[12304, 128], [1, 256]], offset=1280, dtype=dt.bfloat16, dynamic_ap_info=None, memref='zone_12194', memsetref='zone_12194_set', shape_register=None, bass_ap=None)
E   Shadow view of prior READ:555
E   Shadow view of current WRITE:2021
E   Prior Instruction Traceback:
E     File "test_sim_stack_falcon_t5_olmo_t5dec_b.py", line 1161, in test_tile_stack_falcon_t5_olmo_t5dec_b
E       _rtest()
E     File "test_sim_stack_falcon_t5_olmo_t5dec_b.py", line 867, in test_tile_stack_falcon_t5_olmo_t5dec_b
E       _ret = tile_stack_falcon_t5_olmo_t5dec_b_kernel(tc, ins, outs)
E     File "src/main.py:7, in tile_stack_falcon_t5_olmo_t5dec_b_kernel
E       schedule__run(program, ins, outs)
E     File "src/schedule.py:33, in schedule__run
E       t5enc.attention()
E     File "src/t5enc/layer.py:58, in attention
E       common_order__run(t5enc_config__ATTENTION, self._attention_steps())
E     File "src/common/order.py:5, in common_order__run
E       steps[step[0]](*map(int, step[1:].split(".")))
E     File "src/t5enc/layer.py:133, in <lambda>
E       "Q": lambda i: t5enc_qkv__project_qk(self, 0, i)(),
E     File "src/t5enc/qkv.py:29, in t5enc_qkv__project_qk
E       e.project(t5enc_qkv__two_halves(bank), e.w_qkv[which], e.xt[:, :, common_hw__tokens(i)])
E     File "src/common/program.py:58, in project
E       last = self.products(out[:, n, :], common_products__onto_columns(w, x, m), **how)
E     File "src/common/program.py:55, in products
E       return common_products__accumulate(self, out, pairs, each=self.ex.covered if self.covers and self.ex else None, **how)
E     File "src/common/products.py:7, in common_products__accumulate
E       inst = layer.nc.tensor.matmul(out, lhsT=lhsT, rhs=rhs, start=start, stop=stop, **how)
E   Current Instruction Traceback:
E     File "test_sim_stack_falcon_t5_olmo_t5dec_b.py", line 1161, in test_tile_stack_falcon_t5_olmo_t5dec_b
E       _rtest()
E     File "test_sim_stack_falcon_t5_olmo_t5dec_b.py", line 867, in test_tile_stack_falcon_t5_olmo_t5dec_b
E       _ret = tile_stack_falcon_t5_olmo_t5dec_b_kernel(tc, ins, outs)
E     File "src/main.py:7, in tile_stack_falcon_t5_olmo_t5dec_b_kernel
E       schedule__run(program, ins, outs)
E     File "src/schedule.py:33, in schedule__run
...
E       trigger = self.tc.nc.gpsimd.remote_dma_broadcast_einops(
E     File "concourse/bass.py", line 830, in remote_dma_broadcast_einops
E   (The other workers' errors are in this exception's `raised`, and on stderr.)
1 failed
~~~

## Why

The change puts xt at the start of zone (src/t5enc/plan.py), where a peer's mix 2 also lands. In ATTENTION (src/t5enc/config.py) it adds H1, which awaits mix 1 with hold=True ahead of M2; Q4 and Q5, which read xt, come before M1. The changed kernel passed. With the hold alone removed, the detector raised RaceCondition on zone_12194: a broadcast from mixt0 issued by core 5 wrote zone without proper synchronization with core 0's PE matmul read in a Q step. These runs do not isolate what orders the other overlaps, such as xt over w_down1 and g_a_row with g_c_row.

Where xt and mix 2 shared zone in these runs, the kernel passed with mix 1's arrival held before M2 and raced when that arrival kept its place without the hold.

Read before the verdict: src/t5enc/plan.py:1-80, src/schedule.py:8-60, src/t5dec/layer.py:17-62, src/t5dec/plan.py:4-60, src/olmo/layer.py:150-190, src/common/arena.py:1-80, docs/trainium-docs/programming-models/02-tile.md:44-100.
